# Will this change to a Trainium2 kernel pass its check?

The kernel runs 4 model parts in a row (falcon, t5enc, olmo, t5dec) on the 8 cores of one Trainium2 chip. It is written with Tile and Bass and kept as a source tree under src/, which a build step joins into one file. The check builds it, runs it in the instruction-level simulator with the race detector on, and compares the outputs with a reference. The source before the change passes.

## The change

~~~diff
--- a/src/common/handover.py
+++ b/src/common/handover.py
@@ -1,5 +1,5 @@
 from src.common.arena import BANKS, in_bytes
-from src.common.base import BF16, P
+from src.common.base import BF16, P, flat
 from src.common.plan import PASSED
 class Rows:
     def __init__(self, tiles, per, width):
@@ -11,12 +11,6 @@
             raise IndexError(i)
         n = i % self.per
         return self.tiles[i // self.per][:, n * self.width : (n + 1) * self.width]
-    def own_columns(self, layer, out):
-        sync, per = layer.nc.sync, self.per
-        for n, tile_ in enumerate(self.tiles):
-            mine = layer.mine(sync, out.shape[2])
-            src = tile_.rearrange("p (g n) -> p g n", g=per)[:, :, mine]
-            layer.stream.plain(out[:, per * n : per * n + per, :], src)
     def keep(self, layer):
         self.dram = layer.nc.dram_tensor(layer.name + "_x", [P * len(self), self.width], BF16)
         for i in range(len(self)):
@@ -24,9 +18,18 @@
     def own_rows(self, layer, out, n):
         rows = self.dram.rearrange("(i r) d -> r i d", i=len(self))[layer.mine(layer.nc.sync, n), :, :]
         layer.stream.plain(out, rows.rearrange("t i (b c) -> (t b) i c", b=P // n))
+class Turned:
+    def __init__(self, pairs, ssq):
+        self.pairs, self.ssq = pairs, ssq
+        halves = (slice(0, 16 * P), slice(16 * P, 32 * P))
+        self.tiles = [flat(pair[:])[:, half] for pair in pairs for half in halves]
+    def __len__(self):
+        return len(self.tiles)
+    def __getitem__(self, i):
+        return self.tiles[i].rearrange("p (k t) -> p k t", t=P)
 class Step:
-    def __init__(self, name, act, mbytes=0.0):
-        self.name, self.act, self.mbytes = name, act, mbytes
+    def __init__(self, name, act, mbytes=0.0, engine="sp", us=0.0, behind=()):
+        self.name, self.act, self.mbytes, self.engine, self.us, self.behind = name, act, mbytes, engine, us, behind
 def load_step(layer, name, loads, mbytes=0.0, **how):
     return Step(name, lambda after: layer.stream.load(loads(), after=after, name="early_" + name, **how), mbytes)
 def take(layer, before, stage):
--- a/src/common/norms.py
+++ b/src/common/norms.py
@@ -13,9 +13,9 @@
     nc.scalar.activation(out, out, ACTF.Exp, scale=-0.5)
 def square_sum(nc, junk, values, out):
     return nc.scalar.activation(out=junk, in_=values, func=ACTF.Square, accum_out=out)
-def split_in_two(engine, out, column):
-    engine.tensor_copy(out[:, 0:1], column)
-    engine.tensor_tensor(out[:, 1:2], column, out[:, 0:1], ALU.subtract)
+def split_in_two(engine, out, columns):
+    engine.tensor_copy(out[:, 0, :], columns)
+    engine.tensor_tensor(out[:, 1, :], columns, out[:, 0, :], ALU.subtract)
 def sum_over_cores(nc, out, rows, pick, **how):
     return accumulate(nc, out, [(rows, pick)], **how)
 def rows_of(nc, column, out, rowf):
@@ -24,8 +24,6 @@
         nc.gpsimd.partition_broadcast(out[:, 32 * q : 32 * q + 32], rowf[32 * q : 32 * q + 1, :], channels=P)
 def as_rows(vector):
     return vector.rearrange("(n p) -> n p", p=P)
-def in_runs(vector):
-    return vector.rearrange("(p n) -> p n", p=P)
 def on_all(vector, n):
     return vector.unsqueeze(0).broadcast_to((P, n))
 def turn_row(nc, ps, row, one, out):
--- a/src/common/planner.py
+++ b/src/common/planner.py
@@ -118,8 +118,11 @@
         a = self.op(name + ".wait", {name: (us, lambda: None)}, [sent], lag=0.0)
         return self.op(name, {"pool": (0.1, lambda: self.ex.settle(group))}, [a], prio, scope=name)
     def early(self, steps, prio):
+        done = {}
         for step in steps:
-            self.op(step.name, {"sp": (step.mbytes / 0.29, lambda step=step: step.act(None))}, prio=prio)
+            ways = {step.engine: (step.us or step.mbytes / 0.29, lambda step=step: step.act(None))}
+            lag = 4.0 if step.engine == "sp" else SEM_US
+            done[step.name] = self.op(step.name, ways, [done[name] for name in step.behind], prio, lag=lag)
     def column(self, name, i):
         tile, at = self.vec[name]
         return tile[:, at + i : at + i + 1]
--- a/src/falcon/kernel.py
+++ b/src/falcon/kernel.py
@@ -4,7 +4,7 @@
 from src.common.sections import Relay
 from src.falcon.attention import plan_attention, plan_exchange_mix
 from src.falcon.config import NB, NS
-from src.falcon.mlp import plan_down, plan_load_w_down, plan_load_w_up, plan_up
+from src.falcon.mlp import plan_down, plan_load_w_down, plan_load_w_up, plan_rest, plan_up
 from src.falcon.oproj_ln2 import plan_ln2, plan_loads_o, plan_o_proj
 from src.falcon.plan import ATTENTION, BANKS, DOWN, HEAP, PLACES, SPAN, attention_landings, down_landings
 from src.falcon.start import plan_start, plan_zero_scores
@@ -29,6 +29,7 @@
     sent = [plan_exchange_mix(k, s, mix_src[s], mixed[2 * s : 2 * s + 2]) for s in range(NS)]
     stats = [plan_o_proj(k, s, sent[s]) for s in range(NS)]
     k.h2_in = [plan_ln2(k, s, stats[s]) for s in range(NS)]
+    k.rest = [plan_rest(k, s, mixed) for s in range(NS)]
     qkv = lambda b: [k.k_done[b], k.q_done[b], k.v_done[b], k.v_done[b + 1]]
     plan_load_w_up(k, 0, k.x_read, 1.3, pace=k.k_done[4])
     plan_load_w_up(k, 2, [*k.x2_ready, k.x_done[1]], 1.4, pace=k.k_done[4])
@@ -49,6 +50,7 @@
 def down(k, early):
     k.ex.open(DOWN, down_landings(k))
     k.relay = Relay(k.tc, "down", ("summed", "copied"))
+    k.credit, k.stored = {}, {}
     for s in range(NS):
         plan_down(k, s)
     k.early(early, 70)
--- a/src/falcon/mlp.py
+++ b/src/falcon/mlp.py
@@ -1,12 +1,14 @@
 from concourse import bass
-from src.common.base import ACTF, ALU, F32, KB, P, cut_in
+from src.common.base import ACTF, ALU, BF16, F32, KB, P, cut_in, flat
 from src.common.exchange import BY_RANK
+from src.common.norms import square_sum
+from src.common.ordering import follow
 from src.common.planner import Later, act_us, dve_us, mm_us
-from src.common.psum import accumulate, affine
+from src.common.psum import accumulate, affine, transposes
 from src.common.routes import ALL_ENGINES, NEAR_ENGINES, rows_to_rank0, store_on_rank0, swap
 from src.common.stream import Load
 from src.falcon.config import DC, KD, KF, NS
-from src.falcon.plan import UP_ORDER, down_order, down_tags
+from src.falcon.plan import UP_ORDER, down_order, down_tags, rows_buffer
 def plan_load_w_up(k, q, deps, prio, pace=None, late=0):
     w = k.w_up[q] = k.several(f"w_up{q}", 4, [P, 4, 512])
     def loads(i):
@@ -45,11 +47,14 @@
             return last
         ready = [last, k.ready_vec["b_up"], *after]
         k.hid_ready[s][q] = k.op(f"{tag}.{q}.gelu", {"act": (1.1, act)}, ready, 6, closes=[first], scope=tag)
+def plan_rest(k, s, after):
+    rest = k.tile(f"rest{s}", [P, DC], F32, at="rest", plus=s * 2 * KB)
+    add_bias = lambda: k.nc.vector.tensor_tensor(rest[:], k.x2[s][:], k.b_down[:], ALU.add)
+    return rest, k.op(f"down{s}.base", {"dve": (0.6, add_bias)}, [k.x2_done[s], *after], 45)
 def plan_down(k, s):
     nc, tag = k.nc, f"down{s}"
-    rest = k.tile(f"rest{s}", [P, DC], F32, at="rest", plus=s * 2 * KB)
-    add_bias = lambda: nc.vector.tensor_tensor(rest[:], k.x2[s][:], k.b_down[:], ALU.add)
-    base = k.op(f"{tag}.base", {"dve": (0.6, add_bias)}, [k.hid_ready[s][0]], 50 + s, scope=tag)
+    rest, base = k.rest[s]
+    own = rows_buffer(k, s)[:, 0, :]
     got = {c: base for c in range(0, DC, P)}
     for n, (i, lo, width) in enumerate(down_order(s)):
         tag_of, cut = down_tags(s)[n], slice(lo, lo + width)
@@ -67,9 +72,11 @@
         ]
         first, last = k.sum_in_pieces(f"{tag}.{i}.{lo}", acc, tag_of, tag, pieces, mm_us(width, 4))
         def final(acc=acc, cut=cut, width=width):
-            nc.vector.tensor_tensor(k.own_rows[s][:, cut], acc[:, :width], rest[:, cut], ALU.add)
+            nc.vector.tensor_tensor(own[:, cut], acc[:, :width], rest[:, cut], ALU.add)
         ways = {"dve": (0.1 + dve_us(width), final)}
         done = k.op(f"{tag}.final{lo}", ways, [last, *deps], 5, closes=[first], scope=tag)
+        if s < NS - 1:
+            plan_turned(k, s, done)
         plan_output(k, s, lo, width, done)
 def _plan_partial(k, s, i, lo, width, acc, tag_of, pairs, rest, deps):
     nc, tag, cut = k.nc, f"down{s}", slice(lo, lo + width)
@@ -90,19 +97,42 @@
     sent = k.send(f"{name}.send", send, [copied], 8, 3.0)
     add = lambda: nc.vector.tensor_tensor(rest[:, cut], rest[:, cut], into, ALU.add)
     return k.op(f"{name}.add", {"dve": (dve_us(width), add)}, [sent, *set(deps)], 50 + s, scope=tag)
+def plan_turned(k, s, ready):
+    nc, name, own = k.nc, f"xt{s}", rows_buffer(k, s)[:, 0, :]
+    op = lambda step, ways, deps, **kw: k.op(f"{name}.{step}", ways, deps, 6, scope=name, **kw)
+    square = lambda: square_sum(nc, k.squares[:], own, k.own_ssq[:, s : s + 1])
+    ps = Later(lambda: k.psum("st", (P, 4, P), BF16, name="xt"))
+    blocks = [own[:, 256 * h + j : 256 * h + 256 : 2] for h in range(2) for j in range(2)]
+    copy = lambda engine: lambda: affine(nc, engine, k.own_xt[s][:], ps[:])
+    squared = op("squares", {"act": (act_us(DC), square)}, [ready])
+    turn = op("turn", {"pe": (mm_us(P, 4), lambda: transposes(nc, ps.open(), blocks, k.ident[:]))}, [ready], opens="st")
+    copied = op("copy", {"act": (act_us(DC), copy("act")), "dve": (dve_us(DC), copy("dve"))}, [turn], closes=[turn])
+    def send():
+        if s > 0:
+            mark = nc.gpsimd.memset(rows_buffer(k, s - 1)[0:1, 1:5:3, 0:1], 0.0)
+        k.ex.broadcast(name, k.xt[s][:], flat(k.own_xt[s][:]), group="rows", **BY_RANK)
+        if s > 0:
+            follow(k.tc, k.ex.cc.last_trigger.ins, mark.ins, "the buffer of rows is free")
+        else:
+            k.ex.arrive(name)
+    sent = k.send(name + ".send", send, [copied, *([k.stored[s - 1]] if s else [])], 6, 9.0)
+    if s > 0:
+        there = op("there", {name: (6.0, lambda: None)}, [sent])
+        k.credit[s + 1] = [op("credit", {"pool": (0.1, lambda: k.ex.arrive(name, hold=True))}, [there])]
+    if s == NS - 2:
+        send_ssq = lambda: k.ex.gather("ssq", k.ssq_all[:], k.own_ssq[:], group="rows", **BY_RANK)
+        k.send("ssq.send", send_ssq, [sent, squared], 6, 9.0)
 def plan_output(k, s, lo, width, ready):
-    name, cut = f"rows{s}.{lo}", slice(lo, lo + width)
-    def send():
-        if s < NS - 1:
-            k.ex.gather(name, k.landed[s][:], k.own_rows[s][:], group="rows", **BY_RANK)
-        else:
-            landing = lambda r: k.landed[s][:, r, cut]
-            rows_to_rank0(k.ex, name, k.own_rows[s][:, cut], landing, group="rows", quick=width <= P)
+    name, cut, rows = f"rows{s}.{lo}", slice(lo, lo + width), rows_buffer(k, s)
+    group = "rows" if s > 1 else None
+    send = lambda: rows_to_rank0(
+        k.ex, name, rows[:, 0, cut], lambda r: rows[:, r, cut], group=group, quick=width <= P
+    )
     def store(g):
         row = (2 * s + g) * P
         out = cut_in(k.out[row : row + P, :], 4)[:, :, cut]
-        return out, k.landed[s][:, 4 * g : 4 * g + 4, cut]
-    a = k.send(name, send, [ready], 5, 4.0 if s == NS - 1 else 9.0)
+        return out, rows[:, 4 * g : 4 * g + 4, cut]
+    a = k.send(name, send, [ready, *k.credit.get(s, ())], 5, 4.0)
     stores = lambda: store_on_rank0(k, [store(g) for g in range(2)])
-    k.op(f"store{s}.{lo}", {"sp": (0.5, stores)}, [a], 60, scope=f"store{s}")
+    k.stored[s] = k.op(f"store{s}.{lo}", {"sp": (0.5, stores)}, [a], 60, scope=f"store{s}")
 
--- a/src/falcon/oproj_ln2.py
+++ b/src/falcon/oproj_ln2.py
@@ -8,7 +8,7 @@
 from src.falcon.config import DC, FC, NS
 from src.falcon.project import plan_rstd
 def plan_loads_o(k):
-    nc, k.x2, k.x2_ready, k.o_done = k.nc, [], [], {}
+    nc, k.x2, k.x2_ready, k.x2_done, k.o_done = k.nc, [], [], [], {}
     k.w_o = k.several("w_o", 8, [P, 2, DC])
     place = lambda: (k.rank_on(nc.sync) // 4, k.rank_on(nc.sync) % 4)
     def load_w_o(i):
@@ -44,6 +44,7 @@
     add = lambda: nc.vector.tensor_tensor(k.x2[s][:], acc[:], k.x2[s][:], ALU.add)
     stats = lambda: nc.vector.bn_stats(k.st2[s][:, 0, :], k.x2[s][:])
     a = k.op(f"{tag}.add", {"dve": (0.7, add)}, [k.o_done[s], k.x2_ready[s]], 8, closes=[first], scope=tag)
+    k.x2_done.append(a)
     b = k.op(f"{tag}.stats", {"dve": (0.6, stats)}, [a], 8, scope=tag)
     send = lambda: share_in_die(k.ex, f"st{s}", k.st2[s], NEAR_ENGINES, "late")
     return k.send(f"send_st{s}", send, [b], 7, (8.0, 12.0, 13.0, 11.0)[s])
--- a/src/falcon/plan.py
+++ b/src/falcon/plan.py
@@ -1,9 +1,9 @@
 from src.common.arena import places
-from src.common.base import F32, KB, P, flat
+from src.common.base import F32, KB, P
 from src.common.exchange import Block
-from src.common.handover import Rows
+from src.common.handover import Turned
 from src.common.plan import TOP
-from src.falcon.config import D, DC, KD, NS
+from src.falcon.config import DC, KD, NS
 HEAP = (189, 201.875)
 SPAN = (0, TOP)
 PLACES = places(dict(
@@ -15,8 +15,9 @@
     h2=64,
     x2=80,
     mix_src=88,
+    rows0=80, rows1=56,
     x=0, xn=8, h=16, w_qkv=124, v=148, ka=153, qa=161, pt=169, mix=181, junk=182,
-    w_up2=0, w_up3=16, w_down1=124, w_down2=140, recv=156, part=168, rest=181,
+    w_up2=0, w_up3=16, w_down1=124, w_down2=140, recv=156, part=168, own_ssq=180, ssq_all=180.125, rest=181,
 ))
 BANKS = dict(acc=(0, 1), s0=(2,), s1=(3,), st=(4,), pv=(6, 7))
 SLOTS = range(NS)
@@ -33,7 +34,10 @@
 def down_tags(s):
     return "acc s0 acc s1".split() if s < NS - 1 else "acc s0 acc s1 acc s0 acc pv pv s0 acc s1 acc".split()
 DOWN = Block(
-    [f"part{s}_{i}_{lo}" if i else f"rows{s}.{lo}" for s in SLOTS for i, lo, _ in down_order(s)],
+    [
+        *(f"part{s}_{i}_{lo}" if i else f"rows{s}.{lo}" for s in SLOTS for i, lo, _ in down_order(s)),
+        *(f"xt{s}" for s in SLOTS[:-1]), "ssq",
+    ],
     groups=["parts", "rows"],
 )
 def attention_landings(k):
@@ -44,9 +48,14 @@
     k.st2 = k.several("st2", NS, [P, 4, 6], F32)
     return [t[:] for t in (k.h_mid, k.h_in, *k.mix_in, *k.h2, *k.st2)]
 def down_landings(k):
-    k.landed = k.several("rows", NS, [P, 8, DC], at="w_o")
-    k.own_rows = [*k.several("own_rows", NS - 1, [P, DC], at="mix_src"), k.landed[NS - 1][:, 0, :]]
-    k.rows = Rows([flat(t[:]) for t in k.landed[: NS - 1]], 2, D)
+    k.landed = [k.tile(f"rows{n}", [P, 8, DC]) for n in range(2)]
+    k.xt = k.several("xt", NS - 1, [P, 8, DC], at="w_o")
+    k.own_xt = k.several("own_xt", NS - 1, [P, 4, P], at="mix_src")
+    k.own_ssq, k.ssq_all = k.tile("own_ssq", [P, NS - 1], F32), k.tile("ssq_all", [P, 8, NS - 1], F32)
+    k.squares = k.tile("squares", [P, DC], at="mix_src", plus=(NS - 1) * KB)
+    k.turned = Turned(k.xt, k.ssq_all[:])
     k.recv = k.several("recv", NS, [P, 3, DC])
-    return [t[:] for t in (*k.recv, *k.landed)]
+    return [t[:] for t in (*k.recv, *k.landed, *k.xt, k.ssq_all)]
+def rows_buffer(k, s):
+    return k.landed[s % 2]
 
--- a/src/t5enc/ffn.py
+++ b/src/t5enc/ffn.py
@@ -28,7 +28,7 @@
 def ffn_unit(e, i):
     nc, banks = e.nc, [e.next_bank() for _ in range(NF)]
     done = {
-        ("sum", NF): [e.w_g, e.w_u, e.xy[i]],
+        ("sum", NF): [e.w_g, e.w_u, e.x.pairs[i // 2]],
         ("scale", NF): [*banks, e.rb2[i % 2]],
         ("gate", NF): [],
         ("product", NF): [*e.gu, *e.gl, e.hid[i]],
--- a/src/t5enc/kernel.py
+++ b/src/t5enc/kernel.py
@@ -2,20 +2,19 @@
 from src.common.constants import ones_where
 from src.common.handover import take, take_over
 from src.common.ordering import run_script
-from src.common.psum import idle
 from src.common.sections import Relay
 from src.t5enc.attention import attend, mix, normalize, scores, softmax, transpose_p
-from src.t5enc.config import KT_D, NF, NT
+from src.t5enc.config import NF, NT
 from src.t5enc.ffn import combine, down, ffn_unit, ffn_up, send_out, send_partials, store_out
 from src.t5enc.plan import (
     ATTENTION, FEED_FORWARD, FREE_BANK, HAND_OVER, HAND_OVER_BANKS, O_BANK, PT_BANKS, SCORE_BANKS, SETS, START,
     START_BANKS, TAIL_SETS, in_blocks, landings,
 )
-from src.t5enc.project import first_k, project_qk, project_v, row_broadcast, row_stats, scale_qk, transpose_x
+from src.t5enc.project import project_qk, project_v, residual_t, row_broadcast, row_stats
 from src.t5enc.tiles import (
     Encoder, constants, early_steps, early_tiles, ffn_tiles, landing_tiles, load_down, load_rest, tiles,
 )
-from src.t5enc.wo import ffn_columns, ffn_row, ffn_row_on_pool, ffn_stats, project_o, residual_t, send_xy
+from src.t5enc.wo import ffn_columns, ffn_row, ffn_row_on_pool, ffn_stats, project_o, send_xy
 def make(program, before):
     e = Encoder(program)
     take(e, before, "up")
@@ -23,12 +22,12 @@
     return e, early_steps(e)
 def attention(e, before):
     take_over(e, before, "down")
-    tiles(e, before.rows)
+    tiles(e, before.turned)
     e.relay = Relay(e.tc, "ffn", ("sum", "scale", "gate", "product"))
     banks = e.eight_banks()
     e.use_banks([banks[n] for n in START_BANKS])
     constants(e)
-    e.x.own_columns(e, e.xs)
+    row_stats(e)
     load_rest(e)
     start(e)
     landing_tiles(e)
@@ -60,23 +59,12 @@
         self.e.use_banks(banks)
         run_script(script, self.steps)
 def start(e):
-    evacs, first = [], []
-    def project_k(i):
-        if i == 0:
-            first.extend(e.next_bank() for _ in range(2))
-            first_k(e, first, 0, KT_D // 2)
-        elif i == 1:
-            first_k(e, first, KT_D // 2, KT_D)
-            evacs.extend(lambda n=n, bank=bank: scale_qk(e, 1, n, bank) for n, bank in enumerate(first))
-        else:
-            evacs.append(project_qk(e, 1, i))
+    evacs = []
     run_script(START, {
-        "B": lambda n: idle(e.nc, e.next_bank()[:], e.const.ident, n),
-        "T": lambda i: transpose_x(e, i),
-        "U": lambda i: row_stats(e, i),
         "R": lambda i: row_broadcast(e, e.split[:, 2 * i : 2 * i + 2], e.rb[:, i * P : (i + 1) * P]),
-        "K": project_k,
+        "K": lambda i: evacs.append(project_qk(e, 1, i)),
         "E": lambda: evacs.pop(0)(),
+        "Y": lambda i: residual_t(e, i),
         "Q": lambda i: project_qk(e, 0, i)(),
         "V": lambda b: project_v(e, b)(),
     })
@@ -91,7 +79,6 @@
         "N": lambda i: normalize(e, i),
         "M": lambda i: mix(e, i),
         "H": lambda i: e.ex.arrive(("mix", i), hold=True),
-        "Y": lambda i: residual_t(e, i),
         "V": lambda b: project_v(e, b)(),
         "Q": lambda i: project_qk(e, 0, i)(),
         "O": lambda i: project_o(e, i),
--- a/src/t5enc/plan.py
+++ b/src/t5enc/plan.py
@@ -1,12 +1,11 @@
 from src.common.arena import in_a_row, places, slots
 from src.common.base import BF16, F32, P, cut_in
 from src.common.exchange import Block
-from src.t5enc.config import DC, KT_D, NT, N_NEXT, N_PB, N_PT, N_SN, SSQ_GROUPS, T
+from src.t5enc.config import DC, NT, N_NEXT, N_PB, N_PT, N_SN, SSQ_GROUPS, T
 EARLY_HEAP, HEAP = (31, 32), (194, 201.875)
 PLACES = places(dict(
     w_k=0, w_q=8, w_v=16, qt=28,
     w_d0=0, w_d1=16,
-    xy=32,
     w_o=56, w_g=64, kt=84, xres=87, **in_a_row(90, mixq0=512, mixq1=512, mixt0=512, mixt1=512),
     mix01=92, hid=92,
     **in_a_row(92, res2=512, res3=512, res4=512, res5=512),
@@ -19,15 +18,12 @@
 BLOCK, BLOCK2, BLOCK3, SCRATCH = 20 * 1024, 12 * 1024, 7 * 1024, 24 * 1024
 IN_BLOCK = dict(
     mix=(slots(0, NT - 2, 4096), [8, 2 * P], BF16),
-    xt=((0,), [KT_D // 2, T], BF16),
     pout=(slots(0, 2, 4096), [8, DC], BF16),
     half=((8192,), [4, DC], F32),
     part=((12288, 16384), [8, DC], BF16),
     rb=((12288,), [T], F32),
-    xs=((16384,), [NT, DC], BF16),
 )
 IN_BLOCK2 = dict(
-    xt=((0,), [KT_D // 2, T], BF16),
     part=(slots(0, 3, 4096), [8, DC], BF16),
 )
 IN_BLOCK3 = dict(
@@ -40,7 +36,6 @@
     sn=(slots(0, N_SN, T * 4), [T], F32),
     pb=(slots(_PB, N_PB, T * 2), [NT, P], BF16),
     pt=(slots(_PT, N_PT, T * 2), [NT, P], BF16),
-    junk=((_PT,), [8 * DC], BF16),
 )
 START_BANKS = (5, 6, 7, 0, 1, 2, 3, 4)
 PT_BANKS, O_BANK, FREE_BANK, SCORE_BANKS = (0, 1), 2, 3, (4, 6)
@@ -49,9 +44,9 @@
 SETS = Block([(kind, i) for kind, n in KINDS.items() for i in range(n)])
 TAIL_SETS = [(kind, i) for kind in ("part", "out") for i in range(KINDS[kind], NT)]
 def landings(e):
-    return in_blocks(e) + [t[:] for t in (e.mix01, *e.xy, *e.ssq)]
+    return in_blocks(e) + [t[:, 0:16] for t in e.xy[::2]] + [t[:] for t in (e.mix01, *e.ssq)]
 def in_blocks(e):
-    return [e.xs[:, NT - 1, DC - 16 :], e.xt[1][:, 0, 0:16], e.xyraw[:, 0, 0:16]]
+    return [e.block("part", 1)[:, 7, DC - 16 :], e.block2("part", 0)[:, 0, 0:16], e.xyraw[:, 0, 0:16]]
 def part_view(e, i):
     if i in (0, NT - 1):
         return e.block("part", 1 if i == 0 else 0)
@@ -61,7 +56,7 @@
 def spare_landings(e):
     return [e.block("part", 0), e.block2("part", 0)]
 def xy_view(e, i):
-    return cut_in(e.xy[i][:], 8)
+    return cut_in(e.xy[i], 8)
 def out_view(e, i):
     return xy_view(e, i) if i < N_NEXT else part_view(e, i - 2)
 def ssq_group(i):
@@ -71,12 +66,11 @@
     view = e.ssq[n][:].rearrange("p (r k c) -> p r k c", r=8, c=32)
     return view[:, :, SSQ_GROUPS[n].index(i), :]
 START = """
-    T0 U0 B1 T1 U1 B1 K0 T2 R0 K1 E R1 U2 E T3 K2 R2 E U3 T4 K3 R3 U4 E T5 K4 R4 K5 E U5
-    R5 E Q0 V0
+    K0 R0 E K1 R1 E K2 R2 E Y0 Y1 K3 R3 E Y2 Y3 K4 R4 E Y4 Y5 K5 R5 E Q0 V0
 """
 ATTENTION = """
     L0 S0 Q2 S1 Q1 P0 V5 S2 V1 P1 V4 S3 V3 P2 S4 V2 L1 P3 S5 A0 Q3 A1 N0 P4 M0 A2 P5 S6 Q4 S7 A3 N1
-    Q5 P6 M1 S8 A4 Y0 P7 Y3 A5 S9 N2 O0 P8 A6 X0 S10 H1 A7 M2 N3 P9 S11 O1
+    Q5 P6 M1 S8 A4 P7 A5 S9 N2 O0 P8 A6 H1 X0 S10 A7 M2 N3 P9 S11 O1
 """
 HAND_OVER = """
     A8 M3 A9 N4 P10 P11 X1 M4 A10 A11 F0 N5 O2 O3 M5
--- a/src/t5enc/project.py
+++ b/src/t5enc/project.py
@@ -1,38 +1,27 @@
-from src.common.base import ALU, BF16, P, cut_in
-from src.common.norms import inv_rms, split_in_two, square_sum
-from src.common.psum import accumulate, affine, column_on_all, times_columns, times_row, transposes
-from src.t5enc.config import D, DC, DH, HEADS, KT_D, RMS_EPS
+from src.common.base import ALU, AX, P, cut_in
+from src.common.norms import inv_rms, split_in_two
+from src.common.psum import affine, column_on_all, product, times_row
+from src.t5enc.config import D, DC, DH, HEADS, NT, RMS_EPS
 from src.t5enc.tiles import backwards
-def transpose_x(e, i):
-    nc, tokens = e.nc, slice(i * P, (i + 1) * P)
-    acts = 4 if i < 2 else 2
-    blocks = e.x[i].rearrange("p (k j) -> p j k", j=KT_D)
-    views = [cut_in(e.next_bank()[:].bitcast(BF16), 8) for _ in range(2)]
-    for n, view in enumerate(views):
-        transposes(nc, view, [blocks[:, 8 * n + j, :] for j in range(8)], e.const.ident[:])
-    def scale(lo, hi):
-        n, slots = lo // 8, slice(lo % 8, lo % 8 + hi - lo)
-        times_columns(nc, e.xt[n][:, slots, tokens], views[n][:, slots, :], e.g_a[:, lo:hi])
-    scale(0, 8)
-    for j in range(8, 8 + acts):
-        affine(nc, "act", e.xt[1][:, j - 8, tokens], views[1][:, j - 8, :], e.g_af[:, j : j + 1])
-    scale(8 + acts, 16)
-def xt_slot(e, k, i):
-    return e.xt[k // 8][:, k % 8, i * P : (i + 1) * P]
-def row_stats(e, i):
-    square_sum(e.nc, e.scratch("junk"), e.x[i], e.ssx[:, i : i + 1])
-    rstd_of(e, e.ssx[:, i : i + 1], e.rstd[:, i : i + 1], e.split[:, 2 * i : 2 * i + 2])
+def row_stats(e):
+    by_tile = e.x.ssq.rearrange("p (g c) s -> p s g c", g=2)
+    e.nc.vector.tensor_reduce(out=cut_in(e.ssx[:], NT // 2), in_=by_tile, axis=AX.X, op=ALU.add)
+    inv_rms(e.nc, e.nc.vector, e.rstd[:], e.ssx[:], D, RMS_EPS, e.minus_half[:])
+    split_in_two(e.nc.vector, e.split[:].rearrange("p (i two) -> p two i", two=2), e.rstd[:])
+def residual_t(e, i):
+    own = e.x[i][:, e.mine(e.nc.scalar, 2), :]
+    affine(e.nc, "act", e.xres[:, :, i * P : (i + 1) * P], own)
 def rstd_of(e, ssq, rstd, split=None):
     inv_rms(e.nc, e.nc.gpsimd, rstd, ssq, D, RMS_EPS, e.const.minus_half[:, 0:1])
     if split is not None:
-        split_in_two(e.nc.gpsimd, split, rstd)
+        split_in_two(e.nc.gpsimd, cut_in(split, 2), rstd)
 def row_broadcast(e, split, out_row):
     column_on_all(e.nc, e.next_bank()[:, 0:P], split, e.const.ident[:], out_row)
 def project_qk(e, which, i):
     bank, w = e.next_bank(), e.w_qkv[which]
     for m in range(2):
         cols = slice(m * P, (m + 1) * P)
-        accumulate(e.nc, bank[:, cols], ((w[:, k, cols], xt_slot(e, k, i)) for k in range(KT_D)))
+        product(e.nc, bank[:, cols], w[:, :, cols], e.x[i])
     return lambda: scale_qk(e, which, i, bank)
 def scale_qk(e, which, i, bank):
     out = (e.qt, e.kt)[which][:, :, i * P : (i + 1) * P]
@@ -43,17 +32,8 @@
         e.nc.vector.scalar_tensor_tensor(out, backwards(ps), 0.125, backwards(rb), ALU.mult, ALU.mult)
     else:
         times_row(e.nc, out, ps, row)
-def first_k(e, banks, lo, hi):
-    for i, bank in enumerate(banks):
-        for k0 in range(lo, hi, 4):
-            for m in range(2):
-                cols = slice(m * P, (m + 1) * P)
-                accumulate(
-                    e.nc, bank[:, cols], ((e.w_qkv[1][:, k, cols], xt_slot(e, k, i)) for k in range(k0, k0 + 4)),
-                    start=k0 == 0 and m == 0, stop=k0 + 4 == KT_D and m == 1, skip_group_check=True,
-                )
 def project_v(e, b):
     bank = e.next_bank()
-    accumulate(e.nc, bank[:, 0:DC], ((xt_slot(e, k, b), e.w_qkv[2][:, k, :]) for k in range(KT_D)))
+    product(e.nc, bank[:, 0:DC], e.x[b], e.w_qkv[2])
     return lambda: affine(e.nc, "dve", e.v[:, b, :, 0:DH], cut_in(bank[:, 0:DC], HEADS), e.rstd[:, b : b + 1])
 
--- a/src/t5enc/tiles.py
+++ b/src/t5enc/tiles.py
@@ -1,11 +1,11 @@
 from concourse import bass
 from src.common.arena import Region, Turns, in_bytes
-from src.common.base import F32, P
-from src.common.handover import Rows, load_step
+from src.common.base import F32, P, cut_in
+from src.common.handover import Rows, Step, load_step
 from src.common.layer import Layer
-from src.common.norms import in_runs
+from src.common.psum import times_columns
 from src.common.softmax import exponents
-from src.common.stream import Load, by_partition, by_tile
+from src.common.stream import Load, by_tile
 from src.t5enc.config import D, D0, DC, DH, FC, HEADS, KT_D, NB, NF, NT, N_NEXT, N_XY, SSQ_GROUPS, STRIP, T
 from src.t5enc.plan import (
     BLOCK, BLOCK2, BLOCK3, EARLY_HEAP, HEAP, IN_BLOCK, IN_BLOCK2, IN_BLOCK3, IN_SCRATCH, PLACES, SCRATCH,
@@ -22,7 +22,7 @@
 def early_tiles(e):
     t = e.tile
     e.w_qkv = [t(name, [P, KT_D, DC]) for name in ("w_q", "w_k", "w_v")]
-    e.g_a, e.g_af = t("g_a", [P, KT_D]), t("g_af", [P, KT_D], F32)
+    e.g_a, e.minus_half = t("g_a", [P, KT_D]), t("minus_half", [P, NT], F32)
     e.ssx, e.rstd, e.split = t("ssx", [P, NT], F32), t("rstd", [P, NT], F32), t("split", [P, 2 * NT])
 def tiles(e, x):
     t = e.tile
@@ -33,8 +33,7 @@
     e.block2 = Region(t("block2", [P, BLOCK2 // 2]), IN_BLOCK2)
     e.block3 = Region(t("block3", [P, BLOCK3 // 2]), IN_BLOCK3)
     e.scratch = Region(t("scratch", [P, SCRATCH // 2]), IN_SCRATCH)
-    e.rb, e.xs, e.xyraw = e.block("rb"), e.block("xs"), e.block3("xyraw")
-    e.xt = [e.block("xt"), e.block2("xt")]
+    e.rb, e.xyraw = e.block("rb"), e.block3("xyraw")
     e.bias = e.several("bias", HEADS, [P, STRIP])
     e.w_o = t("w_o", [P, KT_D, DC])
     e.w_g, e.w_u = t("w_g", [P, KT_D, FC]), t("w_u", [P, KT_D, FC])
@@ -51,29 +50,43 @@
     e.ssq2, e.rstd2, e.split2 = t("ssq2", [P, 8 * NT], F32), t("rstd2", [P, NT], F32), t("split2", [P, 2 * NT])
     e.nmax, e.rinv = t("nmax", [P, 2 * 2 * NT], F32), t("rinv", [P, NT, HEADS], F32)
 def landing_tiles(e):
-    e.xy = e.several("xy", NT, [P, 16 * P])
-    e.rows = Rows([t[:] for t in e.xy[:N_NEXT]], 1, D)
+    e.xy = e.x.tiles
+    e.rows = Rows(e.xy[:N_NEXT], 1, D)
     e.ssq = [e.tile(f"ssq_in{n}", [P, 8 * 32 * len(group)]) for n, group in enumerate(SSQ_GROUPS)]
 def ffn_tiles(e):
     e.gu, e.gl, e.rb2 = e.several("gu", 3, [P, 2 * P]), e.several("gl", 3, [P, P]), e.several("rb2_", 2, [P, P], F32)
     e.hid, e.outp = e.several("hid", NT, [P, NF * P]), e.several("outp", 2, [P, DC])
     e.sst = e.several("sst", 2, [P, 8 * 32])
+def scale_weight(e, which, lo, hi):
+    w = e.w_qkv[which][:, lo:hi, :]
+    times_columns(e.nc, w, w, e.g_a[:, lo:hi])
 def constants(e):
     nc = e.nc
     exponents(nc, e.rstd[:, 0:1], e.const.minus_half[:, 0:1])
     for col in (*e.ssqcol, e.colf):
         nc.vector.memset(col[:], 0.0)
     nc.vector.memset(e.v[:, :, :, DH : DH + 1], 1.0)
-    nc.vector.tensor_copy(e.g_af[:], e.g_a[:])
 def backwards(ap):
     *outer, (step, n) = ap.ap
     return bass.AP(ap.tensor, ap.offset + (n - 1) * step, [*outer, [-step, n]])
 def early_steps(e):
-    w = lambda which, name: lambda: [Load(e.w_qkv[which][:], by_partition(e.ins[name]))]
-    g_a = lambda: [Load(e.g_a[:], in_runs(e.ins["g_a"][:]))]
+    def load(name):
+        w = e.w_qkv["qkv".index(name[2])]
+        rows = e.ins[name].rearrange("(r p j) n -> p r (j n)", p=P, j=2)
+        return [Load(w[:].rearrange("p (r j) n -> p r (j n)", j=2), rows, [w[:]])]
+    def gains(_):
+        e.nc.gpsimd.memset(e.minus_half[:], -0.5)
+        with e.nc.allow_non_contiguous_dma(reason="2048 gains, 2 at a time"):
+            e.stream.plain(cut_in(e.g_a[:], 8), e.ins["g_a"][:].rearrange("(r p j) -> p r j", p=P, j=2))
+    def scale(name, lo):
+        return lambda _: scale_weight(e, "qkv".index(name[2]), lo, lo + 4)
+    names = ("w_k", "w_q", "w_v")
     return [
-        load_step(e, "g_a", g_a, 0.01), load_step(e, "w_k", w(1, "w_k"), 1.0), load_step(e, "w_q", w(0, "w_q"), 1.0),
-        load_step(e, "w_v", w(2, "w_v"), 1.0),
+        Step("g_a", gains, 0.1), *(load_step(e, name, lambda name=name: load(name), 1.0) for name in names),
+        *(
+            Step(f"{name}g{lo}", scale(name, lo), engine="dve", us=1.15, behind=("g_a", name))
+            for name in names for lo in range(0, KT_D, 4)
+        ),
     ]
 def load_rest(e):
     strip = lambda h: bass.AP(e.ins["pos_bias"], h * NB, [[1, P], [1, STRIP]])
--- a/src/t5enc/wo.py
+++ b/src/t5enc/wo.py
@@ -1,15 +1,10 @@
-from src.common.base import ACTF, ALU, BF16, P, cut_in
+from src.common.base import ACTF, ALU, P, cut_in
 from src.common.exchange import BY_RANK
 from src.common.norms import rows_of
-from src.common.psum import accumulate, affine, product, transposes
+from src.common.psum import accumulate, affine, product
 from src.t5enc.config import N_XY, SSQ_GROUPS
 from src.t5enc.plan import mix_view, ssq_group, ssq_view, xy_view
 from src.t5enc.project import row_broadcast, rstd_of
-def residual_t(e, i):
-    view = e.next_bank()[:].bitcast(BF16)[:, 0 : 6 * P]
-    blocks = [e.xs[:, i + k, m * P : (m + 1) * P] for m in range(2) for k in range(3)]
-    transposes(e.nc, cut_in(view, 6), blocks, e.const.ident[:])
-    affine(e.nc, "dve", e.xres[:, :, i * P : (i + 3) * P], cut_in(view, 2))
 def project_o(e, i):
     nc, bank = e.nc, e.next_bank()
     mix = mix_view(e, i).rearrange("p r (j t) -> p (r j) t", j=2)
~~~

## Review

The change moves the transposed second-layer input into broadcasts named xt and reuses two row buffers. Hazards: reused row buffers and memory places. How do broadcast, gather and arrive in src/common/exchange.py count and wait?

~~~text
$ cat -n src/common/exchange.py | sed -n '1,80p'
1	from contextlib import ExitStack
2	from concourse import bass
3	from src.common.base import CORES, ENG, WHOLE_CHIP
4	from src.common.ordering import note_own_send, skip_own_sends, skip_triggers
5	from src.common.routes import address, arms
6	BY_RANK = dict(repeat="R p f -> S p R f")
7	ROWS = dict(repeat="R p f -> S (R p) f")
8	SPREAD = dict(repeat="R (i j) f -> S (R i) (j f)", sizes={"i": 16, "j": 8})
9	class Block:
10	    def __init__(self, sets, groups=(), like=()):
11	        self.sets, self.groups, self.like = list(sets), list(groups), dict(like)
12	        assert len(set(self.sets)) == len(self.sets) and set(self.like) <= set(self.sets)
13	        self.slots = len(self.sets) - len(self.like) + len(self.groups)
14	class Set:
15	    def __init__(self, slot):
16	        self.slot, self.triggers = slot, []
17	        self.forget()
18	    def expect(self, count, into, ranks=range(CORES)):
19	        for rank in ranks:
20	            self.owed[rank] += count
21	            self.into[rank].append(into)
22	    def forget(self):
23	        self.owed, self.into = dict.fromkeys(range(CORES), 0), {r: [] for r in range(CORES)}
24	class Group:
25	    def __init__(self, slot):
26	        self.slot, self.due, self.sources = slot, dict.fromkeys(range(CORES), 0), {r: [] for r in range(CORES)}
27	    def note(self, rank, source, count):
28	        self.due[rank] += count
29	        self.sources[rank].append(source)
30	class Exchange:
31	    def __init__(self, tc):
32	        self.tc, self.nc, self.cc, self._open = tc, tc.nc, None, None
33	    def open(self, block, landings):
34	        assert self._open is None, "the block before is still open"
35	        self._open, landings = ExitStack(), list(landings)
36	        self.cc = self._open.enter_context(
37	            self.tc.collective(replica_groups=WHOLE_CHIP, sems=block.slots, shared_outs=landings)
38	        )
39	        free, self._sets = iter(self.cc.sems), {}
40	        for name in block.sets:
41	            shared = name in block.like
42	            self._sets[name] = Set(self._sets[block.like[name]].slot if shared else next(free))
43	        self._groups = {name: Group(next(free)) for name in block.groups}
44	    def close(self):
45	        for name in self._groups:
46	            self.settle(name)
47	        owing = [name for name, one in self._sets.items() if any(one.owed.values())]
48	        assert not owing, f"nobody awaits {owing}"
49	        self._open.close()
50	        self._open = None
51	    def broadcast(self, name, dst, src, *, group=None, **pattern):
52	        one, group = self._sets[name], group and self._groups[group]
53	        one.expect(self.cc.remote_dma_broadcast_einops(
54	            dst, src, remote_sem=one.slot, local_sem=group.slot if group else None, **pattern
55	        ), dst)
56	        one.triggers.append(self.cc.last_trigger.ins)
57	        note_own_send(self.tc, self.cc.last_trigger.ins)
58	        if group:
59	            for rank in range(CORES):
60	                group.note(rank, src, self.nc.gpsimd.remote_dma_broadcast_local_sem_inc)
61	    def arrive(self, name, into=None, hold=False):
62	        one = self._sets[name]
63	        owed, landed = set(one.owed.values()), one.into[0]
64	        assert len(owed) == 1, f"{name} brings the cores different counts: {one.owed}"
65	        one.forget()
66	        return self.cc.wait_inc(one.slot, *owed, acquire=landed if into is None else into, block_collective=hold)
67	    def arrive_on(self, rank, *names):
68	        for one in (self._sets[name] for name in names):
69	            self.cc.wait_inc(one.slot, one.owed[rank], acquire=one.into[rank])
70	    def forget(self, *names):
71	        for name in names:
72	            self._sets[name].forget()
73	    def gather(self, name, dst, src, **how):
74	        self.broadcast(name, dst, src, **how)
75	        return self.arrive(name)
76	    def skip_own(self, name, inst):
77	        skip_triggers(self.tc, inst.ins, self._sets[name].triggers)
78	    def send(self, name, moves, *, group=None, then=None, apart=False):
79	        group, plans = group and self._groups[group], {rank: moves(rank) for rank in range(CORES)}
80	        set_of = lambda rank: self._sets[name(rank) if callable(name) else name]
~~~

The first lines showed broadcast adding a local count to a group just when a group is named, and arrive waiting for all owed counts of one set. The change calls rows_to_rank0 without a group for s below 2. What do send and settle do, above all for a send with no group?

~~~text
$ cat -n src/common/exchange.py | sed -n '78,117p'
78	    def send(self, name, moves, *, group=None, then=None, apart=False):
79	        group, plans = group and self._groups[group], {rank: moves(rank) for rank in range(CORES)}
80	        set_of = lambda rank: self._sets[name(rank) if callable(name) else name]
81	        for rank, plan in plans.items():
82	            lanes = [engine for engines, _, _ in plan for engine in engines]
83	            assert len(set(lanes)) == len(lanes), (rank, lanes)
84	            for engines, src, to in plan:
85	                for dst_rank, landing in to:
86	                    set_of(rank).expect(len(engines), landing, [dst_rank])
87	                if group:
88	                    group.note(rank, src, len(engines))
89	        for arm, rank in arms(self.tc, [ENG.Pool]):
90	            sem, fused = set_of(rank).slot.sem, []
91	            for engines, src, to in plans[rank]:
92	                found = [(landing, *address(arm, dst_rank, engines)) for dst_rank, landing in to]
93	                into = [bass.Dst(landing, rid=rid, pnc=pnc, write_sem=sem) for landing, rid, pnc, _ in found]
94	                fused.append(bass.RemoteDMATransfer(dma_engine_mask=found[0][3], srcs=[src], dsts=into))
95	            if fused:
96	                sent = self.cc.remote_dma_fused(fused, local_sem=group.slot if group else None)
97	                if apart:
98	                    skip_own_sends(self.tc, sent.ins, "it shares no bytes with the broadcasts before it")
99	            if then:
100	                then(rank)
101	    def settle(self, name):
102	        group = self._groups[name]
103	        due, group.due = group.due, dict.fromkeys(range(CORES), 0)
104	        if not any(due.values()):
105	            return
106	        sources, group.sources = group.sources, {r: [] for r in range(CORES)}
107	        def wait(count, aps):
108	            return self.cc.wait_inc(group.slot, count, acquire_for_writing=aps, block_collective=True)
109	        if len(set(due.values())) == 1:
110	            every = []
111	            for ap in (ap for r in range(CORES) for ap in sources[r]):
112	                if not any(ap is one for one in every):
113	                    every.append(ap)
114	            return wait(due[0], every)
115	        for _, rank in arms(self.tc, [ENG.Pool]):
116	            if due[rank]:
117	                wait(due[rank], sources[rank])
~~~

Those lines showed that sends without a group get local_sem None. Open hazard: final of s=2 writes slot 0 of rows0. What do the libraries say of local_sem and acquire_for_writing?

~~~text
$ grep -rnE 'local_sem|acquire_for_writing|shared_outs|block_collective' lib/concourse
(library or docs, not printed)
~~~

That Tile tracks a send without a local semaphore is likely, but a guess so far. Next hazard: rest is now placed earlier. The placement table put junk at 182 and mix at 181, both under rest from 181 on, and base depends on x2_done and mixed after the change. What do the operations of src/falcon/attention.py do with mix and mix_src?

~~~text
$ cat -n src/falcon/attention.py | sed -n '50,126p'
50	                if last:
51	                    maxed.append(d)
52	    return maxed
53	def _bf16_pair(small, lo):
54	    return cut_in(small.tile[:, lo : lo + P].bitcast(BF16), 2)
55	def _plan_maximum_row(k, j, op, m8, maxed, small):
56	    nc, mc, q = k.nc, k.m_cols[j % 2], slice(j * P, (j + 1) * P)
57	    def cols():
58	        nc.vector.tensor_scalar(
59	            mc[:].rearrange("p a (b c) -> p a b c", b=2)[:, :, ::-1, 0], cut_in(m8[:], 2),
60	            -1.0, None, ALU.mult,
61	        )
62	    def turn_max():
63	        small.open()
64	        transposes(nc, _bf16_pair(small, 0), [mc[:, pair, :] for pair in range(2)], k.ident[:])
65	    def put(engine):
66	        for e, r in ((0, slice(64, 67)), (1, slice(0, 3))):
67	            affine(nc, engine, k.qa[r, :, e, q], _bf16_pair(small, 0)[r])
68	    a = op("cols", {"dve": (0.1, cols)}, maxed, 0.3)
69	    b = op("turn_max", {"pe": (mm_us(P, 2), turn_max)}, [a], 0.1, opens="pv")
70	    return op("aux_q", {"dve": (0.55, lambda: put("dve")), "act": (0.8, lambda: put("act"))}, [b], 0.1), b
71	def _plan_weights(k, j, pair, op, small, ready):
72	    nc, q, exps = k.nc, slice(j * P, (j + 1) * P), []
73	    pts = Later(lambda: k.tile("pt", [P, 2, NB, P], bufs=3))
74	    for b0 in range(0, j + 1, 4):
75	        nb = min(4, j + 1 - b0)
76	        st = Later(lambda: k.psum("st", (P, 2, 4, P)))
77	        def pe(b0=b0, nb=nb, st=st):
78	            t = st.open()
79	            for e in range(2):
80	                for i in range(nb):
81	                    b = b0 + i
82	                    nc.tensor.matmul(
83	                        t[:, e, i, :], lhsT=k.ka[:, pair, e, b * P : (b + 1) * P], rhs=k.qa[:, pair, e, q],
84	                        start=True, stop=(b < j),
85	                    )
86	                    if b == j:
87	                        add_mask(nc, t[:, e, i, :], k.ident[:], k.mask_t[:], start=False, stop=True)
88	        def act(b0=b0, nb=nb, st=st):
89	            t = pts.tile if b0 else pts.open()
90	            exponents(nc, t[:, :, b0 : b0 + nb, :], st[:, :, :nb, :], scale=0.125)
91	        cost = mm_us(P, 2 * nb + (2 if b0 + nb > j else 0))
92	        sc = op(f"st{pair}.{b0}", {"pe": (cost, pe)}, [ready], 0.2, opens="st")
93	        exps.append(op(f"exp{pair}.{b0}", {"act": (act_us(2 * nb * P), act)}, [sc], 0.2, closes=[sc]))
94	        k.last_exp = exps[-1]
95	    def weigh():
96	        for e in range(2):
97	            h = 2 * pair + e
98	            product(nc, _mixed(small)[:, h, :], pts[:, e, :, :], k.v[:, :, h, :], range(j + 1))
99	    deps = [*exps, *(k.v_done[b] for b in range(j + 1))]
100	    return op(f"pv{pair}", {"pe": (mm_us(DH + 1, 2 * (j + 1)), weigh)}, deps, 0.0)
101	def _mixed(small):
102	    return cut_in(small.tile[:, P : P + HC * (DH + 1)], HC)
103	def _plan_mix(k, j, op, small, weighed, opener, mix_src):
104	    nc, mix = k.nc, k.tile("mix", [P, HC, DH], bufs=2)
105	    def divide():
106	        o, rec = _mixed(small), k.tile("rec", [P, HC], F32, bufs=2)
107	        divide_heads(nc, mix[:], o[:, :, 0:DH], o[:, :, DH], rec[:])
108	    def turn_mix():
109	        heads = [flat(mix[:, 2 * f : 2 * f + 2, :]) for f in range(2)]
110	        transposes(nc, _bf16_pair(small, 0), heads, k.ident[:])
111	    def out(engine):
112	        for f in range(2):
113	            affine(nc, engine, mix_src[:, j % 2, f, :], _bf16_pair(small, 0)[:, f, :], bias=k.column("b_v", f))
114	    d = op("divide", {"dve": (0.75, divide)}, weighed, 0.0)
115	    e = op("turn_mix", {"pe": (mm_us(P, 2), turn_mix)}, [d], 0.0)
116	    return op("mix", {"act": (0.6, lambda: out("act")), "dve": (0.5, lambda: out("dve"))}, [e], 0.0, closes=[opener])
117	def plan_exchange_mix(k, s, mix_src, deps):
118	    def moves(rank):
119	        place = lambda to: k.mix_in[s][:, rank ^ to, :, :]
120	        own, other = mix_src[:, rank // 4, :, :], mix_src[:, 1 - rank // 4, :, :]
121	        far = [(engines, other, [(to, place(to)) for to in cores]) for engines, cores in other_die(rank)]
122	        return [(NEAR_ENGINES, own, [(to, place(to)) for to in same_die(rank)]), *far]
123	    def send():
124	        k.ex.send(f"mix{s}", moves, group="late")
125	        k.ex.arrive(f"mix{s}", [k.mix_in[s][:]])
126	    return k.send(f"send_mix{s}", send, deps, 8, (8.0, 8.0, 10.0, 16.0)[s])
~~~

New hazard: base may read b_down before its load is emitted. Which operations of src/falcon/oproj_ln2.py load, add to and read x2 and b_down, and in which order?

~~~text
$ cat -n src/falcon/oproj_ln2.py | sed -n '8,69p'
8	from src.falcon.config import DC, FC, NS
9	from src.falcon.project import plan_rstd
10	def plan_loads_o(k):
11	    nc, k.x2, k.x2_ready, k.o_done = k.nc, [], [], {}
12	    k.w_o = k.several("w_o", 8, [P, 2, DC])
13	    place = lambda: (k.rank_on(nc.sync) // 4, k.rank_on(nc.sync) % 4)
14	    def load_w_o(i):
15	        def loads():
16	            g, _ = place()
17	            gi = g * -1 + 1 if i & 4 else g
18	            row = (gi * 4 + k.in_die(nc.sync, i & 3)) * FC
19	            return [Load(k.w_o[i][:], k.ins["w_o"][bass.ds(row, FC), :].rearrange("(f p) n -> p f n", p=P))]
20	        return loads
21	    k.ready_w_o = [k.load(f"w_o{i}", 0.25, load_w_o(i), prio=1.2, pace=k.k_done[4]) for i in range(8)]
22	    b_o, k.b_down = k.tile("b_o", [P, DC], at="x", plus=4 * KB), k.tile("b_down", [P, DC])
23	    biases = lambda: [Load(t[:], on_all(k.ins[n][:], DC)) for t, n in ((b_o, "b_o"), (k.b_down, "b_down"))]
24	    bias = k.load("biases", 0.25, biases, [k.x_done[1]], prio=1.1)
25	    for s in range(NS):
26	        xs = k.tile(f"xs{s}", [P, DC], at="x", plus=s * KB)
27	        x2 = k.tile(f"x2_{s}", [P, DC], F32, at="x2", plus=s * 2 * KB)
28	        def load(s=s, xs=xs):
29	            g, c = place()
30	            return [Load(xs[:], k.ins["x"][bass.ds((g + 2 * s) * P, P), bass.ds(c * DC, DC)])]
31	        def add(xs=xs, x2=x2):
32	            nc.vector.tensor_tensor(x2[:], xs[:], b_o[:], ALU.add)
33	        ld = k.load(f"xs{s}", 0.13, load, [k.x_done[0]], prio=1.1)
34	        k.x2.append(x2)
35	        k.x2_ready.append(k.op(f"x2_{s}", {"dve": (0.6, add)}, [ld, bias, k.k_done[2]], 9))
36	def plan_o_proj(k, s, arrived):
37	    nc, tag = k.nc, f"o{s}"
38	    where = "acc" if s < NS - 1 else "s0"
39	    acc = Later(lambda: k.psum(where, (P, DC), name="o"))
40	    pairs = lambda i: lambda: [(k.mix_in[s][:, i, f, :], k.w_o[i][:, f, :]) for f in range(2)]
41	    prio = 27 if s == 0 else 30 + s
42	    pieces = [(lambda t: t[:], pairs(i), [arrived, k.ready_w_o[i]], i == 0, i == 7, prio) for i in range(8)]
43	    first, k.o_done[s] = k.sum_in_pieces(tag, acc, where, tag, pieces, mm_us(DC, 2))
44	    add = lambda: nc.vector.tensor_tensor(k.x2[s][:], acc[:], k.x2[s][:], ALU.add)
45	    stats = lambda: nc.vector.bn_stats(k.st2[s][:, 0, :], k.x2[s][:])
46	    a = k.op(f"{tag}.add", {"dve": (0.7, add)}, [k.o_done[s], k.x2_ready[s]], 8, closes=[first], scope=tag)
47	    b = k.op(f"{tag}.stats", {"dve": (0.6, stats)}, [a], 8, scope=tag)
48	    send = lambda: share_in_die(k.ex, f"st{s}", k.st2[s], NEAR_ENGINES, "late")
49	    return k.send(f"send_st{s}", send, [b], 7, (8.0, 12.0, 13.0, 11.0)[s])
50	def plan_ln2(k, s, arrived):
51	    nc, tag = k.nc, f"ln2_{s}"
52	    op = lambda name, ways, deps, **kw: k.op(f"{tag}.{name}", ways, deps, 7, scope=tag, **kw)
53	    mv = k.tile("ln2_mv", [P, 2], F32, bufs=2)
54	    ag = op("aggr", {"dve": (0.27, lambda: nc.vector.bn_aggr(mv[:], k.st2[s][:]))}, [arrived])
55	    rs, ready = plan_rstd(k, f"{tag}.rs", mv, ag, 7)
56	    xn = k.tile("ln2_xn", [P, DC], bufs=2)
57	    def norm():
58	        nc.vector.tensor_scalar(xn[:], k.x2[s][:], mv[:, 0:1], rs[:], ALU.subtract, ALU.mult)
59	    tp = Later(lambda: k.psum("s1", (P, 4, P), BF16, name="ln2_t"))
60	    def turn():
61	        transposes(nc, tp.open(), [xn[:, i * P : (i + 1) * P] for i in range(4)], k.ident[:])
62	    def out():
63	        for i in range(4):
64	            affine(nc, "act", k.h2[s][:, 0, i, :], tp[:, i, :], k.column("g_m", i), k.column("b_m", i))
65	    n = op("norm", {"dve": (0.4, norm)}, [ready])
66	    t = op("turn", {"pe": (mm_us(P, 4), turn)}, [n], opens="s1")
67	    e = op("out", {"act": (1.5, out)}, [t, k.ready_vec["g_m"]], closes=[t])
68	    send = lambda: share_in_die(k.ex, f"h2_{s}", k.h2[s], ALL_ENGINES, "h2")
69	    return k.send(f"send_h2_{s}", send, [e], 7, (7.0, 9.0, 9.0, 9.0)[s])
~~~

b_down comes with the biases load ahead of x2_ready, so base finds it written, and mix feeds mixed. New hazard: residual_t now orders columns as 2p+j instead of 128m+p. Which column order does project_o in src/t5enc/wo.py add?

~~~text
$ cat -n src/t5enc/wo.py | sed -n '1,58p'
1	from src.common.base import ACTF, ALU, BF16, P, cut_in
2	from src.common.exchange import BY_RANK
3	from src.common.norms import rows_of
4	from src.common.psum import accumulate, affine, product, transposes
5	from src.t5enc.config import N_XY, SSQ_GROUPS
6	from src.t5enc.plan import mix_view, ssq_group, ssq_view, xy_view
7	from src.t5enc.project import row_broadcast, rstd_of
8	def residual_t(e, i):
9	    view = e.next_bank()[:].bitcast(BF16)[:, 0 : 6 * P]
10	    blocks = [e.xs[:, i + k, m * P : (m + 1) * P] for m in range(2) for k in range(3)]
11	    transposes(e.nc, cut_in(view, 6), blocks, e.const.ident[:])
12	    affine(e.nc, "dve", e.xres[:, :, i * P : (i + 3) * P], cut_in(view, 2))
13	def project_o(e, i):
14	    nc, bank = e.nc, e.next_bank()
15	    mix = mix_view(e, i).rearrange("p r (j t) -> p (r j) t", j=2)
16	    for m in range(2):
17	        cols = slice(m * P, (m + 1) * P)
18	        product(nc, bank[:, cols], e.w_o[:, :, cols], mix)
19	    tokens = slice(i * P, (i + 1) * P)
20	    xy = e.xyraw[:, :, tokens]
21	    nc.vector.tensor_tensor(xy, cut_in(bank[:, 0 : 2 * P], 2), e.xres[:, :, tokens], ALU.add)
22	    pay = e.xyp[i % N_XY]
23	    for m in range(2):
24	        affine(nc, "dve", pay[:, m * P : (m + 1) * P], xy[:, m, :], e.g_m[:, m : m + 1])
25	    sq = e.sq[i % N_XY]
26	    nc.scalar.activation(out=cut_in(sq[:], 2), in_=xy, func=ACTF.Square)
27	def send_xy(e, i):
28	    nc = e.nc
29	    e.ex.broadcast(("xy", i), xy_view(e, i), e.xyp[i % N_XY][:], **BY_RANK)
30	    e.ex.arrive(("xy", i))
31	    sq = e.sq[i % N_XY]
32	    bank = e.next_bank()
33	    accumulate(nc, bank[:, 0:1], ((sq[:, m * P : (m + 1) * P], e.const.ones[:, 0:1]) for m in range(2)))
34	    n = ssq_group(i)
35	    col, rows, k = e.ssqcol[i % 2], e.ssqrow[n], SSQ_GROUPS[n].index(i)
36	    nc.vector.tensor_copy(col[:, 0:1], bank[:, 0:1])
37	    nc.vector.transpose(rows[:, 32 * k : 32 * k + 32], col[:])
38	    if i == SSQ_GROUPS[n][-1]:
39	        landing = cut_in(e.ssq[n][:], 8)
40	        e.ex.broadcast(("ssq", n), landing[0:P:32], rows[0:P:32, :], **BY_RANK)
41	        e.ex.arrive(("ssq", n), [e.ssq[n][:]])
42	def ffn_columns(e, i):
43	    e.nc.vector.transpose(cut_in(e.sst[i % 2][:], 8), ssq_view(e, i))
44	def ffn_stats(e, i):
45	    part, n = e.sst[i % 2][:].rearrange("p (r c) -> p c r", r=8)[:, 0, :], 8
46	    while n > 1:
47	        n //= 2
48	        total = e.ssq2[:, 8 * i + n : 8 * i + 2 * n]
49	        e.nc.gpsimd.tensor_tensor(total, part[:, 0:n], part[:, n : 2 * n], ALU.add)
50	        part = total
51	    if i < 2:
52	        rstd_of(e, part, e.rstd2[:, i : i + 1], e.split2[:, 2 * i : 2 * i + 2])
53	    else:
54	        rstd_of(e, part, e.colf[:, 0:1])
55	def ffn_row(e, i):
56	    row_broadcast(e, e.split2[:, 2 * i : 2 * i + 2], e.rb2[i % 2][:])
57	def ffn_row_on_pool(e, i):
58	    rows_of(e.nc, e.colf, e.rb2[i % 2], e.rowf)
~~~

The diff loads w_q, w_k and w_v in row order 256r+2p+j to match own_xt. Which order do the remaining loads of src/t5enc/tiles.py use for w_o, w_g and w_u?

~~~text
$ cat -n src/t5enc/tiles.py | sed -n '14,93p'
14	    def __init__(self, program):
15	        super().__init__(program, "t5enc", 1, PLACES)
16	        self.space.heap(*in_bytes(EARLY_HEAP))
17	        self.w_d, self.res = {}, {}
18	    def use_banks(self, banks):
19	        self.next_bank = Turns(banks).next
20	    def eight_banks(self):
21	        return [self.bank(n, [P, 512], name=f"bank{n}") for n in range(8)]
22	def early_tiles(e):
23	    t = e.tile
24	    e.w_qkv = [t(name, [P, KT_D, DC]) for name in ("w_q", "w_k", "w_v")]
25	    e.g_a, e.g_af = t("g_a", [P, KT_D]), t("g_af", [P, KT_D], F32)
26	    e.ssx, e.rstd, e.split = t("ssx", [P, NT], F32), t("rstd", [P, NT], F32), t("split", [P, 2 * NT])
27	def tiles(e, x):
28	    t = e.tile
29	    e.space.heap(*in_bytes(HEAP))
30	    e.x = x
31	    e.mix01 = t("mix01", [P, 2, D])
32	    e.block = Region(t("block", [P, BLOCK // 2]), IN_BLOCK)
33	    e.block2 = Region(t("block2", [P, BLOCK2 // 2]), IN_BLOCK2)
34	    e.block3 = Region(t("block3", [P, BLOCK3 // 2]), IN_BLOCK3)
35	    e.scratch = Region(t("scratch", [P, SCRATCH // 2]), IN_SCRATCH)
36	    e.rb, e.xs, e.xyraw = e.block("rb"), e.block("xs"), e.block3("xyraw")
37	    e.xt = [e.block("xt"), e.block2("xt")]
38	    e.bias = e.several("bias", HEADS, [P, STRIP])
39	    e.w_o = t("w_o", [P, KT_D, DC])
40	    e.w_g, e.w_u = t("w_g", [P, KT_D, FC]), t("w_u", [P, KT_D, FC])
41	    e.qt, e.kt = t("qt", [P, 2, T]), t("kt", [P, 2, T])
42	    e.v = t("v", [P, NT, HEADS, DH + 1])
43	    e.xres = t("xres", [P, 2, T])
44	    e.mixq, e.mixt = e.several("mixq", 2, [P, DC]), e.several("mixt", 2, [P, 2 * P])
45	    e.xyp, e.sq = e.several("xyp", N_XY, [P, 2 * P]), e.several("sq", N_XY, [P, 2 * P])
46	    e.g_m = t("g_m", [P, 2])
47	    e.ssqcol = e.several("ssqcol", 2, [P, 32])
48	    e.colf, e.rowf = t("colf", [P, 32], F32), t("rowf", [P, 32], F32)
49	    e.ssqrow = [t(f"ssqrow{n}", [P, 32 * len(group)]) for n, group in enumerate(SSQ_GROUPS)]
50	    e.flip = t("flip", [P, P])
51	    e.ssq2, e.rstd2, e.split2 = t("ssq2", [P, 8 * NT], F32), t("rstd2", [P, NT], F32), t("split2", [P, 2 * NT])
52	    e.nmax, e.rinv = t("nmax", [P, 2 * 2 * NT], F32), t("rinv", [P, NT, HEADS], F32)
53	def landing_tiles(e):
54	    e.xy = e.several("xy", NT, [P, 16 * P])
55	    e.rows = Rows([t[:] for t in e.xy[:N_NEXT]], 1, D)
56	    e.ssq = [e.tile(f"ssq_in{n}", [P, 8 * 32 * len(group)]) for n, group in enumerate(SSQ_GROUPS)]
57	def ffn_tiles(e):
58	    e.gu, e.gl, e.rb2 = e.several("gu", 3, [P, 2 * P]), e.several("gl", 3, [P, P]), e.several("rb2_", 2, [P, P], F32)
59	    e.hid, e.outp = e.several("hid", NT, [P, NF * P]), e.several("outp", 2, [P, DC])
60	    e.sst = e.several("sst", 2, [P, 8 * 32])
61	def constants(e):
62	    nc = e.nc
63	    exponents(nc, e.rstd[:, 0:1], e.const.minus_half[:, 0:1])
64	    for col in (*e.ssqcol, e.colf):
65	        nc.vector.memset(col[:], 0.0)
66	    nc.vector.memset(e.v[:, :, :, DH : DH + 1], 1.0)
67	    nc.vector.tensor_copy(e.g_af[:], e.g_a[:])
68	def backwards(ap):
69	    *outer, (step, n) = ap.ap
70	    return bass.AP(ap.tensor, ap.offset + (n - 1) * step, [*outer, [-step, n]])
71	def early_steps(e):
72	    w = lambda which, name: lambda: [Load(e.w_qkv[which][:], by_partition(e.ins[name]))]
73	    g_a = lambda: [Load(e.g_a[:], in_runs(e.ins["g_a"][:]))]
74	    return [
75	        load_step(e, "g_a", g_a, 0.01), load_step(e, "w_k", w(1, "w_k"), 1.0), load_step(e, "w_q", w(0, "w_q"), 1.0),
76	        load_step(e, "w_v", w(2, "w_v"), 1.0),
77	    ]
78	def load_rest(e):
79	    strip = lambda h: bass.AP(e.ins["pos_bias"], h * NB, [[1, P], [1, STRIP]])
80	    with e.nc.allow_non_contiguous_dma(reason="256 gains, 2 per partition"):
81	        e.stream.plain(e.g_m[:], e.ins["g_m"][:].rearrange("(m p) -> p m", p=P))
82	    loads = [Load(e.bias[h][:], strip(h)) for h in range(HEADS)]
83	    w_o = e.ins["w_o"][:, :].rearrange("(r p j) n -> p r j n", p=P, j=2)
84	    loads.append(Load(e.w_o[:].rearrange("p (r j) n -> p r j n", j=2), w_o, [e.w_o[:]]))
85	    for half in range(2):
86	        for t, n in ((e.w_g, "w_gate"), (e.w_u, "w_up")):
87	            rows = e.ins[n][half * 1024 : (half + 1) * 1024, :]
88	            loads.append(Load(t[:, 8 * half : 8 * half + 8, :], by_tile(rows), [t[:]]))
89	    e.stream.load(loads)
90	def load_down(e, n):
91	    lo, hi = ((0, D0), (D0, NF))[n]
92	    w = e.tile(f"w_d{n}", [P, hi - lo, D])
93	    e.stream.load([Load(w[:], by_tile(e.ins["w_down"][lo * P : hi * P, :]))])
~~~

Lines 16 to 21 of wo.py add xres to w_o columns in order 128m+p, and lines 83 and 84 of tiles.py permute rows of w_o but no columns, while the new xres holds 2p+j. Does mine in src/common/layer.py pick a plain contiguous range?

~~~text
$ cat -n src/common/layer.py | sed -n '1,40p'
1	from concourse import bass
2	from src.common.arena import Arena
3	from src.common.base import BF16, P
4	from src.common.constants import Constants
5	from src.common.exchange import Exchange
6	from src.common.psum import idle
7	from src.common.stream import Stream
8	class Program:
9	    def __init__(self, tc, ins, outs, sbuf, psum):
10	        self.tc, self.nc, self.ins, self.outs = tc, tc.nc, ins, outs
11	        self.arena, self.stream, self.exchange = Arena(sbuf, psum), Stream(tc), Exchange(tc)
12	        self.const = Constants(self)
13	        self._rank = {}
14	    def rank_on(self, engine):
15	        if engine not in self._rank:
16	            self._rank[engine] = engine.partition_id()
17	        return self._rank[engine]
18	class Layer:
19	    def __init__(self, program, name, index, places=()):
20	        self.program, self.name = program, name
21	        self.tc, self.nc, self.out = program.tc, program.nc, program.outs[index]
22	        self.ins = {k.removeprefix(name + "_"): v for k, v in program.ins.items() if k.startswith(name + "_")}
23	        self.space = program.arena.space(name, places)
24	        self.tile, self.several, self.bank = self.space.tile, self.space.several, self.space.bank
25	        self.stream, self.ex, self.const = program.stream, program.exchange, program.const
26	        self.rank_on = program.rank_on
27	        self.t = {}
28	    def sb(self, name, shape, dtype=BF16):
29	        self.t[name] = self.tile(name, shape, dtype)
30	        return self.t[name]
31	    def mine(self, engine, n):
32	        return bass.ds(self.rank_on(engine) * n, n)
33	    def in_die(self, engine, i):
34	        place = self.rank_on(engine) % 4
35	        lo, hi = place % 2, place // 2
36	        lo = lo * -1 + 1 if i & 1 else lo
37	        hi = hi * -1 + 1 if i & 2 else hi
38	        return hi * 2 + lo
39	    def keep_warm(self, n, bank, **how):
40	        idle(self.nc, self.bank(bank, [P, 4, P], name="warm")[:], self.const.ident, n, **how)
~~~

Line 32 shows that mine is a plain contiguous range of n from rank times n, so new slots 2R and 2R+1 hold columns 256R+2p+j. Does src/t5enc/config.py shard w_o or the other inputs with permuted columns that would fit this?

~~~text
$ cat -n src/t5enc/config.py | sed -n '1,28p'
1	from src.common.base import ALL, CORES, P
2	T, D, FF = 768, 2048, 5120
3	NT = T // P
4	HEADS, DH = 4, 64
5	DC = D // CORES
6	FC = FF // CORES
7	KT_D = D // P
8	NF = FC // P
9	RMS_EPS = 1e-6
10	NB = 2 * T - 1
11	STRIP = T + (NT - 1) * P
12	N_SN, N_PB, N_PT = 2, 4, 8
13	N_XY = 3
14	SSQ_GROUPS = ((0,), (1,), (2, 3), (4, 5))
15	N_NEXT = 2
16	D0 = 2
17	def input_shard_spec():
18	    return {
19	        "w_q": (None, ALL),
20	        "w_k": (None, ALL),
21	        "w_v": (None, ALL),
22	        "pos_bias": (ALL, None),
23	        "w_o": (None, ALL),
24	        "g_m": (ALL,),
25	        "w_gate": (None, ALL),
26	        "w_up": (None, ALL),
27	        "w_down": (ALL, None),
28	    }
~~~

The same claim rests on what transposes, affine and product write, since plan_turned fills own_xt through them and project_o multiplies through product. Do src/common/psum.py lines keep block order and row order without any permutation?

~~~text
$ cat -n src/common/psum.py | sed -n '1,58p'
1	from src.common.base import ACTF, ALU, P
2	def accumulate(nc, out, pairs, start=True, stop=True, each=None, **how):
3	    pairs = list(pairs)
4	    for n, (lhsT, rhs) in enumerate(pairs):
5	        last = nc.tensor.matmul(out, lhsT, rhs, start=start and n == 0, stop=stop and n == len(pairs) - 1, **how)
6	        if each:
7	            each(last)
8	    return last
9	def product(nc, out, w, x, ks=None, **how):
10	    return accumulate(nc, out, ((w[:, k, :], x[:, k, :]) for k in (range(w.shape[1]) if ks is None else ks)), **how)
11	def columns_of_row(nc, out, row, one, **how):
12	    n = row.shape[1]
13	    for k in range(n):
14	        last = accumulate(nc, out[:, k : k + 1], [(row[:, k, :], one)], start=k == 0, stop=k == n - 1, **how)
15	    return last
16	def transposes(nc, out, blocks, ident):
17	    for n, block in enumerate(blocks):
18	        last = nc.tensor.transpose(out[:, n, :], block, ident)
19	    return last
20	def add_turned(nc, out, blocks, ident, start, stop):
21	    for n, block in enumerate(blocks):
22	        how = dict(start=start and n == 0, stop=stop, skip_group_check=True)
23	        last = accumulate(nc, out[:, n, :], [(block, ident)], **how)
24	    return last
25	def column_on_all(nc, ps, columns, ident, out):
26	    n, k = columns.shape
27	    accumulate(nc, ps, [(columns[:, i : i + 1].broadcast_to([n, P]), ident) for i in range(k)])
28	    return affine(nc, "dve", out, ps)
29	def idle(nc, out, ident, n, lhsT=None, **how):
30	    wide = ident[:].unsqueeze(1).to_broadcast([P, 4, P])
31	    for _ in range(n):
32	        nc.tensor.matmul(out, ident[:] if lhsT is None else lhsT, wide, **({"start": True, "stop": True} | how))
33	def affine(nc, engine, out, in_, scale=None, bias=None):
34	    if engine == "act":
35	        if bias is None:
36	            return nc.scalar.activation(out=out, in_=in_, func=ACTF.Copy, scale=1.0 if scale is None else scale)
37	        return nc.scalar.activation(
38	            out=out, in_=in_, func=ACTF.Identity, bias=bias, scale=1.0 if scale is None else scale
39	        )
40	    if scale is None and bias is None:
41	        return nc.vector.tensor_copy(out, in_)
42	    if scale is None or bias is None:
43	        one, op = (scale, ALU.mult) if bias is None else (bias, ALU.add)
44	        return nc.vector.tensor_scalar(out, in_, one, None, op)
45	    return nc.vector.tensor_scalar(out, in_, scale, bias, ALU.mult, ALU.add)
46	def by_both(nc, out, in_, dve):
47	    n = in_.shape[1]
48	    if dve:
49	        affine(nc, "dve", out[:, 0:dve, :], in_[:, 0:dve, :])
50	    if dve < n:
51	        affine(nc, "act", out[:, dve:n, :], in_[:, dve:n, :])
52	def turned(nc, ps, blocks, ident, out, engine="dve"):
53	    transposes(nc, ps, blocks, ident)
54	    return affine(nc, engine, out, ps)
55	def times_columns(nc, out, in_, columns):
56	    return nc.vector.tensor_tensor(out, in_, columns.unsqueeze(2).broadcast_to(list(in_.shape)), ALU.mult)
57	def times_row(nc, out, in_, row):
58	    return nc.vector.tensor_tensor(out, in_, row.unsqueeze(1).broadcast_to(list(in_.shape)), ALU.mult)
~~~

No input spec permutes w_o, and psum.py keeps block and column order, so residual and o-projection disagree. Still open is junk under rest at 182. Does each junk write in src/falcon/attention.py precede the maximum that mixed waits for?

~~~text
$ cat -n src/falcon/attention.py | sed -n '12,52p'
12	    maxed = _plan_maximum(k, j, op, m8)
13	    small = Later(lambda: k.psum("pv", (P, 512), F32, name="small"))
14	    ready, turned = _plan_maximum_row(k, j, op, m8, maxed, small)
15	    weighed = [_plan_weights(k, j, pair, op, small, ready) for pair in range(2)]
16	    return _plan_mix(k, j, op, small, weighed, turned, mix_src)
17	def _plan_maximum(k, j, op, m8):
18	    nc, keys, maxed = k.nc, (j + 1) * P, []
19	    q = slice(j * P, (j + 1) * P)
20	    m8a = k.tile("m8a", [P, HC], F32, bufs=2)
21	    for pair in range(2):
22	        for lo in range(0, keys, 512):
23	            n = min(512, keys - lo)
24	            s = [Later(lambda e=e: k.psum(f"s{e}")) for e in range(2)]
25	            def pe(pair=pair, lo=lo, n=n, s=s):
26	                for e in range(2):
27	                    nc.tensor.matmul(
28	                        s[e].open()[:, :n], lhsT=k.qa[:, pair, e, q], rhs=k.ka[:, pair, e, lo : lo + n],
29	                        start=True, stop=True,
30	                    )
31	            deps = [k.q_done[j]] + [k.k_done[b] for b in range(lo // P, (lo + n) // P)] + k.ready_alibi
32	            sc = op(f"s{pair}.{lo}", {"pe": (mm_us(n, 2), pe)}, deps, 0.5, opens=("s0", "s1"))
33	            last = lo + n == keys
34	            for e in range(2):
35	                h = 2 * pair + e
36	                def dve(h=h, e=e, lo=lo, n=n, s=s, last=last):
37	                    if not last:
38	                        row_max(nc, m8a[:, h : h + 1], s[e][:, :n])
39	                        return
40	                    junk, writer = k.junk.pop(0)
41	                    one = nc.vector.tensor_tensor_reduce(
42	                        junk[:, :n], s[e][:, :n], k.mask_q[:, 512 - n :], scale=1.0,
43	                        scalar=(m8a[:, h : h + 1] if lo else MASKED), op0=ALU.add, op1=ALU.max,
44	                        accum_out=m8[:, h : h + 1],
45	                    )
46	                    if writer is not None:
47	                        unordered_writes(k.tc, one.ins, writer)
48	                    k.junk.append((junk, one.ins.name))
49	                d = op(f"max{h}.{lo}", {"dve": (0.1 + n / 960.0, dve)}, [sc], 0.1, closes=[(sc, f"s{e}")])
50	                if last:
51	                    maxed.append(d)
52	    return maxed
~~~

Each junk write at the last block enters maxed, so mixed covers it. Open: final of s=2 overwrites slot 0 of rows0, the source of a send with no group. The earlier grep pointed to open_sends.py line 2. Which completion does Tile await for a source without local_sem?

~~~text
$ cat -n lib/concourse/open_sends.py | sed -n '1,50p'
(library or docs, not printed)
~~~

The open_sends.py header treats resets of the DMA descriptor rings, not writes to the source of a send; that the overwrite of rows0 is covered is likely, but a guess. Does the check show the column mismatch of xres as wrong values?

## Verdict

1. The change broadcasts transposed xt tiles instead of rows and reuses two row buffers.
2. Row buffers: rows_buffer(2) is rows_buffer(0). The mark writes slots 1 and 4, one in each store, and follow puts the broadcast xt1 behind it. credit[2] awaits xt1 ahead of the rows2 send, and credit[3] awaits xt2 likewise. Closed, if Tile tracks the overlap.
3. Slot 0 as a source: the sends of s=0 and s=1 have no group. That Tile orders the overwrite behind them is a guess; likely closed.
4. Rest at 181: mix (attention.py 103-116) and the last-block junk writes (36-51) feed mixed, and biases (oproj_ln2.py 24, 35) precede x2_done. Closed.
5. Layout: plan_turned takes columns 256h+j in steps of 2, so slots 2R and 2R+1 hold columns 256R+2p+j. The weights and g_a of the projections follow that order. The new residual_t copies it into xres[p,j,:]. project_o (wo.py 16-21) adds w_o columns 128m+p; tiles.py 83-84 permutes rows of w_o alone, and g_m is (m p). The old residual_t turned columns 128m+p. Residual and product therefore mix different features: wrong values, the heaviest risk.

Forecast: wrong values.

## The check

~~~text
tile_stack_falcon_t5_olmo_t5dec.py: 49 modules, 3502 lines
Relative error of output 0 in the simulator: 4.741e-03
Relative error of output 1 in the simulator: 1.306e+00
Relative error of output 2 in the simulator: 1.273e+00
Relative error of output 3 in the simulator: 1.288e+00
E   AssertionError: relative error 1.305858e+00 > 2e-2 in output 1
E   assert 1.3058578034502288 < 0.02
1 failed
~~~

## Finding the cause

Output 0 passed at 4.741e-03 and outputs 1 to 3 failed near 1.3, which fits a fault in the second layer. For a patch that turns own blocks in plain column order, what do Load, by_tile and load in src/common/stream.py accept?

~~~text
$ cat -n src/common/stream.py | sed -n '1,51p'
1	from src.common.base import BF16, P, row_bytes
2	from src.common.ordering import follow
3	RING = 16
4	BESIDE_EXCHANGE = 4
5	BUSY, FREE = 2048, 8192
6	class Load:
7	    def __init__(self, out, in_, tiles=None, desc=None):
8	        self.out, self.in_, self.tiles, self.desc = out, in_, tiles if tiles is not None else [out], desc
9	def cut(out, in_, width):
10	    n = out.shape[1]
11	    if len(out.shape) > 2:
12	        some = max(1, width // row_bytes((1, *out.shape[2:]), BF16))
13	        if some > 1 or len(out.shape) == 3 and row_bytes((1, *out.shape[2:]), BF16) == width:
14	            return [(out[:, lo : lo + some], in_[:, lo : lo + some]) for lo in range(0, n, some)]
15	        return [one for k in range(n) for one in cut(out[:, k], in_[:, k], width)]
16	    parts = next(k for k in range(1, n + 1) if n % k == 0 and 2 * n <= width * k)
17	    return [(out[:, lo : lo + n // parts], in_[:, lo : lo + n // parts]) for lo in range(0, n, n // parts)]
18	def by_partition(weight, lo=0, hi=None):
19	    return weight.rearrange("(p k) n -> p k n", p=P)[:, lo:hi, :]
20	def by_tile(weight):
21	    return weight.rearrange("(k p) n -> p k n", p=P)
22	class Stream:
23	    def __init__(self, tc):
24	        self.tc, self.nc = tc, tc.nc
25	        self.ring = [tc.alloc_semaphore(f"weights{n}") for n in range(RING)]
26	        self.issued = 0
27	    def load(self, loads, *, after=None, queue=None, depth=RING, name="stream", fine=None):
28	        queue = queue or self.nc.sync
29	        turns = [self.ring[(self.issued + n) % depth] for n in range(len(loads))]
30	        self.issued += len(loads)
31	        count, done = {}, {}
32	        whole = lambda one: fine is None or one.out.shape[0] < P
33	        pieces = [[(one.out, one.in_)] if whole(one) else cut(one.out, one.in_, fine) for one in loads]
34	        for sem, one, parts in zip(turns, loads, pieces):
35	            count[sem.name] = count.get(sem.name, 0) + 16 * len(parts)
36	            done[sem, count[sem.name]] = list(one.tiles)
37	        count.clear()
38	        with self.tc.tile_critical(done=done, name=name):
39	            section = self.tc.active_crit_inst
40	            for sem, one, parts in zip(turns, loads, pieces):
41	                if count.get(sem.name):
42	                    queue.wait_ge(sem, count[sem.name])
43	                extra = {} if one.desc is None else {"max_dma_last_dim": one.desc}
44	                for out, in_ in parts:
45	                    last = queue.dma_start(out=out, in_=in_, **extra).then_inc(sem, 16)
46	                count[sem.name] = count.get(sem.name, 0) + 16 * len(parts)
47	        if after is not None:
48	            follow(self.tc, section, after.ins, "leave the DMA engines to the exchange")
49	        return last
50	    def plain(self, out, in_, queue=None):
51	        return (queue or self.nc.sync).dma_start(out=out, in_=in_)
~~~

by_tile gives row 128k+p in slot k, and load takes such a view whole when fine is None. Before a choice between plain order everywhere and permuted order downstream, how does src/t5enc/ffn.py use xy, xyraw and w_g?

~~~text
$ cat -n src/t5enc/ffn.py | sed -n '1,77p'
1	from src.common.base import ACTF, ALU, P, cut_in, flat
2	from src.common.exchange import BY_RANK
3	from src.common.psum import accumulate, add_turned, affine, product, times_row
4	from src.common.routes import rows_to_rank0, store_on_rank0
5	from src.common.sections import gated_tiles
6	from src.common.stream import cut
7	from src.t5enc.config import DC, NF, NT, N_NEXT
8	from src.t5enc.plan import out_view, part_view, ssq_group, xy_view
9	from src.t5enc.wo import ffn_columns
10	def ffn_up(e, i, j):
11	    nc, bank = e.nc, e.next_bank()
12	    gate_and_up(e, bank, i, j)
13	    n = NF * i + j
14	    gu, g = e.gu[n % 3], e.gl[n % 3]
15	    def activate():
16	        times_row(nc, cut_in(gu[:], 2), cut_in(bank[:, 0 : 2 * P], 2), e.rb2[i % 2][:])
17	        nc.scalar.activation(out=g[:], in_=gu[:, 0:P], func=ACTF.Gelu_apprx_tanh)
18	    def gate():
19	        nc.vector.tensor_tensor(hid_column(e, i, j), g[:], gu[:, P : 2 * P], ALU.mult)
20	    return activate, gate
21	def gate_and_up(e, bank, i, j):
22	    xy = xy_view(e, i).rearrange("p r (m t) -> p (r m) t", m=2)
23	    for half, w in ((0, e.w_g), (1, e.w_u)):
24	        last = product(e.nc, bank[:, half * P : (half + 1) * P], w[:, :, j * P : (j + 1) * P], xy)
25	    return last
26	def hid_column(e, i, j):
27	    return e.hid[i][:, j * P : (j + 1) * P]
28	def ffn_unit(e, i):
29	    nc, banks = e.nc, [e.next_bank() for _ in range(NF)]
30	    done = {
31	        ("sum", NF): [e.w_g, e.w_u, e.x.pairs[i // 2]],
32	        ("scale", NF): [*banks, e.rb2[i % 2]],
33	        ("gate", NF): [],
34	        ("product", NF): [*e.gu, *e.gl, e.hid[i]],
35	    }
36	    if i + 1 < NT:
37	        done["product", 3] = [e.ssq[ssq_group(i + 1)], e.sst[(i + 1) % 2]]
38	    gu, gl = lambda j: e.gu[j % 3], lambda j: e.gl[j % 3]
39	    with e.relay.section(done):
40	        gated_tiles(
41	            e.relay, nc, NF, 3,
42	            products=lambda j: gate_and_up(e, banks[j], i, j),
43	            scale=lambda j: times_row(nc, cut_in(gu(j)[:], 2), cut_in(banks[j][:, 0 : 2 * P], 2), e.rb2[i % 2][:]),
44	            activate=lambda j: nc.scalar.activation(out=gl(j)[:], in_=gu(j)[:, 0:P], func=ACTF.Gelu_apprx_tanh),
45	            multiply=lambda j: nc.vector.tensor_tensor(hid_column(e, i, j), gl(j)[:], gu(j)[:, P : 2 * P], ALU.mult),
46	            beside=lambda j: ffn_columns(e, i + 1) if j == 3 and i + 1 < NT else None,
47	        )
48	def down(e, i):
49	    nc, out, bank = e.nc, flat(e.block("pout", i)), e.next_bank()
50	    residual = [e.xyraw[:, m, i * P : (i + 1) * P] for m in range(2)]
51	    add_turned(nc, cut_in(bank[:, 0:DC], 2), residual, e.const.ident[:], True, True)
52	    e.res[i] = e.tile(f"res{i}", [P, DC])
53	    affine(nc, "act", e.res[i][:], bank[:, 0:DC])
54	    for n in range(4):
55	        bank, cols = e.next_bank(), slice(512 * n, 512 * n + 512)
56	        pairs = ((hid_column(e, i, k), e.w_d[k][:, cols]) for k in range(NF))
57	        e.last_matmul = accumulate(nc, bank[:], pairs)
58	        affine(nc, "dve" if n == 3 else "act", out[:, cols], bank[:])
59	def send_partials(e, i):
60	    e.ex.broadcast(("part", i), part_view(e, i), e.block("pout", i), rearrange="R p S f -> S p R f")
61	    e.ex.arrive(("part", i))
62	def combine(e, i):
63	    part, half = part_view(e, i), e.block("half")
64	    add = lambda out, a, b: e.nc.vector.tensor_tensor(out, a, b, ALU.add)
65	    e.arrived = add(half, part[:, 0:4, :], part[:, 4:8, :])
66	    add(half[:, 0:2, :], half[:, 0:2, :], half[:, 2:4, :])
67	    add(half[:, 0, :], half[:, 0, :], half[:, 1, :])
68	    add(own_rows(e, i), half[:, 0, :], e.res[i][:])
69	def own_rows(e, i):
70	    return e.outp[i % 2][:] if i < N_NEXT else out_view(e, i)[:, 0, :]
71	def send_out(e, i):
72	    if i < N_NEXT:
73	        e.ex.gather(("out", i), out_view(e, i), own_rows(e, i), **BY_RANK)
74	    else:
75	        rows_to_rank0(e.ex, ("out", i), own_rows(e, i), lambda r: out_view(e, i)[:, r, :])
76	def store_out(e, i):
77	    store_on_rank0(e, cut(e.out[i * P : (i + 1) * P, :], flat(out_view(e, i)), 1024))
~~~

The source after the change also decides the patch. Which lines of src now use xres, own_xt, turned, x.tiles, w_qkv, g_a and xyraw in falcon, t5enc and the shared files?

~~~text
$ grep -rnE 'xres|own_xt|\.turned|x\.tiles|w_qkv|g_a\b|xyraw|by_tile|by_partition' src
src/common/stream.py:18:def by_partition(weight, lo=0, hi=None):
src/common/stream.py:20:def by_tile(weight):
src/t5dec/self_attention.py:25:            times_columns(nc, hT[:, four, :], ps[:, lo : lo + 4, :], st.t["g_a"][:, four])
src/t5dec/plan.py:9:from src.common.stream import Load, by_partition
src/t5dec/plan.py:51:    return [Load(flat(t[:]), flat(by_partition(st.ins[f"{name[0]}_{name[1:]}"])), [t[:]])]
src/t5dec/plan.py:77:    return [*row(st, "g_a", D), *square(st, "wq"), *square(st, "wk")]
src/t5dec/kernel.py:44:    gains(st, "g_a", [P, KD], "o (p k) -> o k p", 0)
src/falcon/tokens.py:26:    k.w_qkv, k.ready_w, k.stats = {}, {}, {}
src/falcon/tokens.py:37:        return plan_turn(k, b, xn, normed, lambda d: h0[:, b, d, :], ("g_a", "b_a"), b + 0.5, ways)
src/falcon/tokens.py:48:        gains = ("g_a" + tag, "b_a" + tag)
src/falcon/tokens.py:55:        return k.turned
src/falcon/tokens.py:61:    k.keep_warm("warm_k", 2, [k.turned], 19.9)
src/falcon/start.py:27:        return [Load(raw[i : i + 1, :], k.ins[name][:].unsqueeze(0), [raw[:]]) for i, name in enumerate(("g_a", "b_a"))]
src/falcon/start.py:39:    k.put_vectors(("g_a", "b_a"), flat(ab[:]), KD, c)
src/falcon/start.py:46:        k.put_vectors(("g_a" + tag, "b_a" + tag), flat(own[:]), n, own_ready)
src/falcon/mlp.py:106:    copy = lambda engine: lambda: affine(nc, engine, k.own_xt[s][:], ps[:])
src/falcon/mlp.py:113:        k.ex.broadcast(name, k.xt[s][:], flat(k.own_xt[s][:]), group="rows", **BY_RANK)
src/falcon/project.py:45:        k.turned, prev, us = t, None, {"act": act_us(P, True), "dve": 0.27}[engine]
src/falcon/project.py:59:            w = k.tile(f"{name}_sb{part}", [P, size, FC], at="w_qkv", plus=(8 * n + 4 * part) * KB)
src/falcon/project.py:66:            k.w_qkv[name, half] = w if parts == 2 else w[:, 8 * half : 8 * half + 8, :]
src/falcon/project.py:82:            w = lambda d, f=f: k.w_qkv[name, d // 8][:, d % 8, f * P : (f + 1) * P]
src/falcon/project.py:109:        pairs = lambda ds=ds: [(lhs(d), k.w_qkv["w_v", d // 8][:, d % 8, :]) for d in ds]
src/falcon/plan.py:19:    x=0, xn=8, h=16, w_qkv=124, v=148, ka=153, qa=161, pt=169, mix=181, junk=182,
src/falcon/plan.py:53:    k.own_xt = k.several("own_xt", NS - 1, [P, 4, P], at="mix_src")
src/falcon/plan.py:56:    k.turned = Turned(k.xt, k.ssq_all[:])
src/t5enc/project.py:7:    by_tile = e.x.ssq.rearrange("p (g c) s -> p s g c", g=2)
src/t5enc/project.py:8:    e.nc.vector.tensor_reduce(out=cut_in(e.ssx[:], NT // 2), in_=by_tile, axis=AX.X, op=ALU.add)
src/t5enc/project.py:13:    affine(e.nc, "act", e.xres[:, :, i * P : (i + 1) * P], own)
src/t5enc/project.py:21:    bank, w = e.next_bank(), e.w_qkv[which]
src/t5enc/project.py:37:    product(e.nc, bank[:, 0:DC], e.x[b], e.w_qkv[2])
src/t5enc/plan.py:9:    w_o=56, w_g=64, kt=84, xres=87, **in_a_row(90, mixq0=512, mixq1=512, mixt0=512, mixt1=512),
src/t5enc/plan.py:31:    xyraw=((4096,), [2, T], BF16),
src/t5enc/plan.py:49:    return [e.block("part", 1)[:, 7, DC - 16 :], e.block2("part", 0)[:, 0, 0:16], e.xyraw[:, 0, 0:16]]
src/t5enc/ffn.py:50:    residual = [e.xyraw[:, m, i * P : (i + 1) * P] for m in range(2)]
src/t5enc/wo.py:15:    xy = e.xyraw[:, :, tokens]
src/t5enc/wo.py:16:    nc.vector.tensor_tensor(xy, cut_in(bank[:, 0 : 2 * P], 2), e.xres[:, :, tokens], ALU.add)
src/t5enc/tiles.py:8:from src.common.stream import Load, by_tile
src/t5enc/tiles.py:24:    e.w_qkv = [t(name, [P, KT_D, DC]) for name in ("w_q", "w_k", "w_v")]
src/t5enc/tiles.py:25:    e.g_a, e.minus_half = t("g_a", [P, KT_D]), t("minus_half", [P, NT], F32)
src/t5enc/tiles.py:36:    e.rb, e.xyraw = e.block("rb"), e.block3("xyraw")
(51 lines in all)
~~~

How do lines 1 to 80 of src/t5enc/tiles.py read after the change, above all the loads of the projection weights and gains?

~~~text
$ cat -n src/t5enc/tiles.py | sed -n '1,80p'
1	from concourse import bass
2	from src.common.arena import Region, Turns, in_bytes
3	from src.common.base import F32, P, cut_in
4	from src.common.handover import Rows, Step, load_step
5	from src.common.layer import Layer
6	from src.common.psum import times_columns
7	from src.common.softmax import exponents
8	from src.common.stream import Load, by_tile
9	from src.t5enc.config import D, D0, DC, DH, FC, HEADS, KT_D, NB, NF, NT, N_NEXT, N_XY, SSQ_GROUPS, STRIP, T
10	from src.t5enc.plan import (
11	    BLOCK, BLOCK2, BLOCK3, EARLY_HEAP, HEAP, IN_BLOCK, IN_BLOCK2, IN_BLOCK3, IN_SCRATCH, PLACES, SCRATCH,
12	)
13	class Encoder(Layer):
14	    def __init__(self, program):
15	        super().__init__(program, "t5enc", 1, PLACES)
16	        self.space.heap(*in_bytes(EARLY_HEAP))
17	        self.w_d, self.res = {}, {}
18	    def use_banks(self, banks):
19	        self.next_bank = Turns(banks).next
20	    def eight_banks(self):
21	        return [self.bank(n, [P, 512], name=f"bank{n}") for n in range(8)]
22	def early_tiles(e):
23	    t = e.tile
24	    e.w_qkv = [t(name, [P, KT_D, DC]) for name in ("w_q", "w_k", "w_v")]
25	    e.g_a, e.minus_half = t("g_a", [P, KT_D]), t("minus_half", [P, NT], F32)
26	    e.ssx, e.rstd, e.split = t("ssx", [P, NT], F32), t("rstd", [P, NT], F32), t("split", [P, 2 * NT])
27	def tiles(e, x):
28	    t = e.tile
29	    e.space.heap(*in_bytes(HEAP))
30	    e.x = x
31	    e.mix01 = t("mix01", [P, 2, D])
32	    e.block = Region(t("block", [P, BLOCK // 2]), IN_BLOCK)
33	    e.block2 = Region(t("block2", [P, BLOCK2 // 2]), IN_BLOCK2)
34	    e.block3 = Region(t("block3", [P, BLOCK3 // 2]), IN_BLOCK3)
35	    e.scratch = Region(t("scratch", [P, SCRATCH // 2]), IN_SCRATCH)
36	    e.rb, e.xyraw = e.block("rb"), e.block3("xyraw")
37	    e.bias = e.several("bias", HEADS, [P, STRIP])
38	    e.w_o = t("w_o", [P, KT_D, DC])
39	    e.w_g, e.w_u = t("w_g", [P, KT_D, FC]), t("w_u", [P, KT_D, FC])
40	    e.qt, e.kt = t("qt", [P, 2, T]), t("kt", [P, 2, T])
41	    e.v = t("v", [P, NT, HEADS, DH + 1])
42	    e.xres = t("xres", [P, 2, T])
43	    e.mixq, e.mixt = e.several("mixq", 2, [P, DC]), e.several("mixt", 2, [P, 2 * P])
44	    e.xyp, e.sq = e.several("xyp", N_XY, [P, 2 * P]), e.several("sq", N_XY, [P, 2 * P])
45	    e.g_m = t("g_m", [P, 2])
46	    e.ssqcol = e.several("ssqcol", 2, [P, 32])
47	    e.colf, e.rowf = t("colf", [P, 32], F32), t("rowf", [P, 32], F32)
48	    e.ssqrow = [t(f"ssqrow{n}", [P, 32 * len(group)]) for n, group in enumerate(SSQ_GROUPS)]
49	    e.flip = t("flip", [P, P])
50	    e.ssq2, e.rstd2, e.split2 = t("ssq2", [P, 8 * NT], F32), t("rstd2", [P, NT], F32), t("split2", [P, 2 * NT])
51	    e.nmax, e.rinv = t("nmax", [P, 2 * 2 * NT], F32), t("rinv", [P, NT, HEADS], F32)
52	def landing_tiles(e):
53	    e.xy = e.x.tiles
54	    e.rows = Rows(e.xy[:N_NEXT], 1, D)
55	    e.ssq = [e.tile(f"ssq_in{n}", [P, 8 * 32 * len(group)]) for n, group in enumerate(SSQ_GROUPS)]
56	def ffn_tiles(e):
57	    e.gu, e.gl, e.rb2 = e.several("gu", 3, [P, 2 * P]), e.several("gl", 3, [P, P]), e.several("rb2_", 2, [P, P], F32)
58	    e.hid, e.outp = e.several("hid", NT, [P, NF * P]), e.several("outp", 2, [P, DC])
59	    e.sst = e.several("sst", 2, [P, 8 * 32])
60	def scale_weight(e, which, lo, hi):
61	    w = e.w_qkv[which][:, lo:hi, :]
62	    times_columns(e.nc, w, w, e.g_a[:, lo:hi])
63	def constants(e):
64	    nc = e.nc
65	    exponents(nc, e.rstd[:, 0:1], e.const.minus_half[:, 0:1])
66	    for col in (*e.ssqcol, e.colf):
67	        nc.vector.memset(col[:], 0.0)
68	    nc.vector.memset(e.v[:, :, :, DH : DH + 1], 1.0)
69	def backwards(ap):
70	    *outer, (step, n) = ap.ap
71	    return bass.AP(ap.tensor, ap.offset + (n - 1) * step, [*outer, [-step, n]])
72	def early_steps(e):
73	    def load(name):
74	        w = e.w_qkv["qkv".index(name[2])]
75	        rows = e.ins[name].rearrange("(r p j) n -> p r (j n)", p=P, j=2)
76	        return [Load(w[:].rearrange("p (r j) n -> p r (j n)", j=2), rows, [w[:]])]
77	    def gains(_):
78	        e.nc.gpsimd.memset(e.minus_half[:], -0.5)
79	        with e.nc.allow_non_contiguous_dma(reason="2048 gains, 2 at a time"):
80	            e.stream.plain(cut_in(e.g_a[:], 8), e.ins["g_a"][:].rearrange("(r p j) -> p r j", p=P, j=2))
~~~

Line 50 of ffn.py and line 16 of wo.py both want plain order, so turning own blocks in plain order likely suits them; the projections then need their weights and gains in that order too. Is cut_in still used in the rest of tiles.py, or must its import go with the gains line?

~~~text
$ cat -n src/t5enc/tiles.py | sed -n '72,107p'
72	def early_steps(e):
73	    def load(name):
74	        w = e.w_qkv["qkv".index(name[2])]
75	        rows = e.ins[name].rearrange("(r p j) n -> p r (j n)", p=P, j=2)
76	        return [Load(w[:].rearrange("p (r j) n -> p r (j n)", j=2), rows, [w[:]])]
77	    def gains(_):
78	        e.nc.gpsimd.memset(e.minus_half[:], -0.5)
79	        with e.nc.allow_non_contiguous_dma(reason="2048 gains, 2 at a time"):
80	            e.stream.plain(cut_in(e.g_a[:], 8), e.ins["g_a"][:].rearrange("(r p j) -> p r j", p=P, j=2))
81	    def scale(name, lo):
82	        return lambda _: scale_weight(e, "qkv".index(name[2]), lo, lo + 4)
83	    names = ("w_k", "w_q", "w_v")
84	    return [
85	        Step("g_a", gains, 0.1), *(load_step(e, name, lambda name=name: load(name), 1.0) for name in names),
86	        *(
87	            Step(f"{name}g{lo}", scale(name, lo), engine="dve", us=1.15, behind=("g_a", name))
88	            for name in names for lo in range(0, KT_D, 4)
89	        ),
90	    ]
91	def load_rest(e):
92	    strip = lambda h: bass.AP(e.ins["pos_bias"], h * NB, [[1, P], [1, STRIP]])
93	    with e.nc.allow_non_contiguous_dma(reason="256 gains, 2 per partition"):
94	        e.stream.plain(e.g_m[:], e.ins["g_m"][:].rearrange("(m p) -> p m", p=P))
95	    loads = [Load(e.bias[h][:], strip(h)) for h in range(HEADS)]
96	    w_o = e.ins["w_o"][:, :].rearrange("(r p j) n -> p r j n", p=P, j=2)
97	    loads.append(Load(e.w_o[:].rearrange("p (r j) n -> p r j n", j=2), w_o, [e.w_o[:]]))
98	    for half in range(2):
99	        for t, n in ((e.w_g, "w_gate"), (e.w_u, "w_up")):
100	            rows = e.ins[n][half * 1024 : (half + 1) * 1024, :]
101	            loads.append(Load(t[:, 8 * half : 8 * half + 8, :], by_tile(rows), [t[:]]))
102	    e.stream.load(loads)
103	def load_down(e, n):
104	    lo, hi = ((0, D0), (D0, NF))[n]
105	    w = e.tile(f"w_d{n}", [P, hi - lo, D])
106	    e.stream.load([Load(w[:], by_tile(e.ins["w_down"][lo * P : hi * P, :]))])
107	    e.w_d |= {k: w[:, k - lo, :] for k in range(lo, hi)}
~~~

The second side of the patch is in src/falcon/mlp.py. How do the changed lines of plan_turned read?

~~~text
$ cat -n src/falcon/mlp.py | sed -n '98,138p'
98	    add = lambda: nc.vector.tensor_tensor(rest[:, cut], rest[:, cut], into, ALU.add)
99	    return k.op(f"{name}.add", {"dve": (dve_us(width), add)}, [sent, *set(deps)], 50 + s, scope=tag)
100	def plan_turned(k, s, ready):
101	    nc, name, own = k.nc, f"xt{s}", rows_buffer(k, s)[:, 0, :]
102	    op = lambda step, ways, deps, **kw: k.op(f"{name}.{step}", ways, deps, 6, scope=name, **kw)
103	    square = lambda: square_sum(nc, k.squares[:], own, k.own_ssq[:, s : s + 1])
104	    ps = Later(lambda: k.psum("st", (P, 4, P), BF16, name="xt"))
105	    blocks = [own[:, 256 * h + j : 256 * h + 256 : 2] for h in range(2) for j in range(2)]
106	    copy = lambda engine: lambda: affine(nc, engine, k.own_xt[s][:], ps[:])
107	    squared = op("squares", {"act": (act_us(DC), square)}, [ready])
108	    turn = op("turn", {"pe": (mm_us(P, 4), lambda: transposes(nc, ps.open(), blocks, k.ident[:]))}, [ready], opens="st")
109	    copied = op("copy", {"act": (act_us(DC), copy("act")), "dve": (dve_us(DC), copy("dve"))}, [turn], closes=[turn])
110	    def send():
111	        if s > 0:
112	            mark = nc.gpsimd.memset(rows_buffer(k, s - 1)[0:1, 1:5:3, 0:1], 0.0)
113	        k.ex.broadcast(name, k.xt[s][:], flat(k.own_xt[s][:]), group="rows", **BY_RANK)
114	        if s > 0:
115	            follow(k.tc, k.ex.cc.last_trigger.ins, mark.ins, "the buffer of rows is free")
116	        else:
117	            k.ex.arrive(name)
118	    sent = k.send(name + ".send", send, [copied, *([k.stored[s - 1]] if s else [])], 6, 9.0)
119	    if s > 0:
120	        there = op("there", {name: (6.0, lambda: None)}, [sent])
121	        k.credit[s + 1] = [op("credit", {"pool": (0.1, lambda: k.ex.arrive(name, hold=True))}, [there])]
122	    if s == NS - 2:
123	        send_ssq = lambda: k.ex.gather("ssq", k.ssq_all[:], k.own_ssq[:], group="rows", **BY_RANK)
124	        k.send("ssq.send", send_ssq, [sent, squared], 6, 9.0)
125	def plan_output(k, s, lo, width, ready):
126	    name, cut, rows = f"rows{s}.{lo}", slice(lo, lo + width), rows_buffer(k, s)
127	    group = "rows" if s > 1 else None
128	    send = lambda: rows_to_rank0(
129	        k.ex, name, rows[:, 0, cut], lambda r: rows[:, r, cut], group=group, quick=width <= P
130	    )
131	    def store(g):
132	        row = (2 * s + g) * P
133	        out = cut_in(k.out[row : row + P, :], 4)[:, :, cut]
134	        return out, rows[:, 4 * g : 4 * g + 4, cut]
135	    a = k.send(name, send, [ready, *k.credit.get(s, ())], 5, 4.0)
136	    stores = lambda: store_on_rank0(k, [store(g) for g in range(2)])
137	    k.stored[s] = k.op(f"store{s}.{lo}", {"sp": (0.5, stores)}, [a], 60, scope=f"store{s}")
~~~

No line of tiles.py but the gains line uses cut_in, so its import goes with the gains line, and line 105 of mlp.py holds the stride of 2. Does plain column order in own_xt, the three projection weights and g_a bring outputs 1 to 3 within tolerance?

The message names output 1 with relative error 1.306; outputs 2 and 3 likely inherit it through the layers behind, while output 0 is right. The changed plan_turned (mlp.py line 105) turns columns 256h+j in steps of 2, so slots 2R and 2R+1 of every x tile hold columns 256R+2p+j. The new residual_t copies these two slots into xres unchanged. project_o (wo.py 16-21 before the change) adds them to w_o columns 128m+p; g_m, w_gate, w_up and the residual in down (ffn.py 50-51) use 128m+p as well. All but the first and last of a core's 256 residual columns therefore land on another feature. The projections hide this, because their weights and g_a are loaded in the order 256r+2p+j. The patch turns plain blocks of 128 columns and loads weights and g_a in the same order.

~~~diff
--- a/src/falcon/mlp.py
+++ b/src/falcon/mlp.py
@@ -102,7 +102,7 @@
     op = lambda step, ways, deps, **kw: k.op(f"{name}.{step}", ways, deps, 6, scope=name, **kw)
     square = lambda: square_sum(nc, k.squares[:], own, k.own_ssq[:, s : s + 1])
     ps = Later(lambda: k.psum("st", (P, 4, P), BF16, name="xt"))
-    blocks = [own[:, 256 * h + j : 256 * h + 256 : 2] for h in range(2) for j in range(2)]
+    blocks = [own[:, i * P : (i + 1) * P] for i in range(4)]
     copy = lambda engine: lambda: affine(nc, engine, k.own_xt[s][:], ps[:])
     squared = op("squares", {"act": (act_us(DC), square)}, [ready])
     turn = op("turn", {"pe": (mm_us(P, 4), lambda: transposes(nc, ps.open(), blocks, k.ident[:]))}, [ready], opens="st")
--- a/src/t5enc/tiles.py
+++ b/src/t5enc/tiles.py
@@ -1,6 +1,6 @@
 from concourse import bass
 from src.common.arena import Region, Turns, in_bytes
-from src.common.base import F32, P, cut_in
+from src.common.base import F32, P
 from src.common.handover import Rows, Step, load_step
 from src.common.layer import Layer
 from src.common.psum import times_columns
@@ -72,12 +72,11 @@
 def early_steps(e):
     def load(name):
         w = e.w_qkv["qkv".index(name[2])]
-        rows = e.ins[name].rearrange("(r p j) n -> p r (j n)", p=P, j=2)
-        return [Load(w[:].rearrange("p (r j) n -> p r (j n)", j=2), rows, [w[:]])]
+        return [Load(w[:], by_tile(e.ins[name]))]
     def gains(_):
         e.nc.gpsimd.memset(e.minus_half[:], -0.5)
-        with e.nc.allow_non_contiguous_dma(reason="2048 gains, 2 at a time"):
-            e.stream.plain(cut_in(e.g_a[:], 8), e.ins["g_a"][:].rearrange("(r p j) -> p r j", p=P, j=2))
+        with e.nc.allow_non_contiguous_dma(reason="2048 gains, 16 per partition"):
+            e.stream.plain(e.g_a[:], e.ins["g_a"][:].rearrange("(k p) -> p k", p=P))
     def scale(name, lo):
         return lambda _: scale_weight(e, "qkv".index(name[2]), lo, lo + 4)
     names = ("w_k", "w_q", "w_v")
~~~

The check likely passes: output 0 stays near 4.7e-03, and outputs 1 to 3 fall below 2e-2, since residual, o-projection, gains and weights then share the order 128k+p. The chief doubt is a second layout fault that the large residual error has hidden.

~~~text
tile_stack_falcon_t5_olmo_t5dec.py: 49 modules, 3501 lines
Relative error of output 0 in the simulator: 4.741e-03
Relative error of output 1 in the simulator: 6.405e-03
Relative error of output 2 in the simulator: 7.263e-03
Relative error of output 3 in the simulator: 8.235e-03
1 passed
~~~

The fix was run again with one part left out at a time (lines of the changed kernel):
- src/falcon/mlp.py:105: needed; without it: E   AssertionError: relative error 1.416208e+00 > 2e-2 in output 1
- src/t5enc/tiles.py:3: not needed, the check passes without it.
- src/t5enc/tiles.py:75: needed; without it: E   AssertionError: relative error 6.101977e-01 > 2e-2 in output 1
- src/t5enc/tiles.py:79: needed; without it: E   AssertionError: relative error 8.667223e-02 > 2e-2 in output 1

What is left of the fix, which passes:

~~~diff
--- a/src/falcon/mlp.py
+++ b/src/falcon/mlp.py
@@ -102,7 +102,7 @@
     op = lambda step, ways, deps, **kw: k.op(f"{name}.{step}", ways, deps, 6, scope=name, **kw)
     square = lambda: square_sum(nc, k.squares[:], own, k.own_ssq[:, s : s + 1])
     ps = Later(lambda: k.psum("st", (P, 4, P), BF16, name="xt"))
-    blocks = [own[:, 256 * h + j : 256 * h + 256 : 2] for h in range(2) for j in range(2)]
+    blocks = [own[:, i * P : (i + 1) * P] for i in range(4)]
     copy = lambda engine: lambda: affine(nc, engine, k.own_xt[s][:], ps[:])
     squared = op("squares", {"act": (act_us(DC), square)}, [ready])
     turn = op("turn", {"pe": (mm_us(P, 4), lambda: transposes(nc, ps.open(), blocks, k.ident[:]))}, [ready], opens="st")
--- a/src/t5enc/tiles.py
+++ b/src/t5enc/tiles.py
@@ -72,12 +72,11 @@
 def early_steps(e):
     def load(name):
         w = e.w_qkv["qkv".index(name[2])]
-        rows = e.ins[name].rearrange("(r p j) n -> p r (j n)", p=P, j=2)
-        return [Load(w[:].rearrange("p (r j) n -> p r (j n)", j=2), rows, [w[:]])]
+        return [Load(w[:], by_tile(e.ins[name]))]
     def gains(_):
         e.nc.gpsimd.memset(e.minus_half[:], -0.5)
-        with e.nc.allow_non_contiguous_dma(reason="2048 gains, 2 at a time"):
-            e.stream.plain(cut_in(e.g_a[:], 8), e.ins["g_a"][:].rearrange("(r p j) -> p r j", p=P, j=2))
+        with e.nc.allow_non_contiguous_dma(reason="2048 gains, 16 per partition"):
+            e.stream.plain(e.g_a[:], e.ins["g_a"][:].rearrange("(k p) -> p k", p=P))
     def scale(name, lo):
         return lambda _: scale_weight(e, "qkv".index(name[2]), lo, lo + 4)
     names = ("w_k", "w_q", "w_v")
~~~

## Why

In the changed kernel, plan_turned in src/falcon/mlp.py turned blocks of every second column, so slots 2R and 2R+1 of an x tile in t5enc held columns 256R+2p+j. The loads of w_q, w_k, w_v and g_a followed that order, but residual_t copied the two slots into xres, which project_o adds to w_o columns in the order 128m+p. Output 1 failed at 1.306. With plain blocks and matching loads it passed at 6.405e-03; leaving out the blocks, the weight load or the gains load gave 1.416, 0.610 and 0.0867. No run altered xres alone.

In the source before the change and in the fix, xres matched the column order of project_o, and the projection weights and g_a matched their x operand; the failing change kept the second match and lost the first.

Read before the verdict: src/common/exchange.py:1-80, src/common/exchange.py:78-117, src/falcon/attention.py:50-126, src/falcon/oproj_ln2.py:8-69, src/t5enc/wo.py:1-58, src/t5enc/tiles.py:14-93, src/common/layer.py:1-40, src/t5enc/config.py:1-28, src/common/psum.py:1-58, src/falcon/attention.py:12-52, lib/concourse/open_sends.py:1-50.
